# Will this change to a Trainium2 kernel pass its check?

The kernel runs 3 model parts in a row (unet, mamba780, pythia1b) on the 8 cores of one Trainium2 chip. It is written with Tile and Bass and kept as a source tree under src/, which a build step joins into one file. The check builds it, runs it in the instruction-level simulator with the race detector on, and compares the outputs with a reference. The source before the change passes.

## The change

~~~diff
--- a/src/common/consts.py
+++ b/src/common/consts.py
@@ -44,5 +44,7 @@
     v.tensor_reduce(m["sel4"], m["identf"].rearrange("p (g k) -> p k g", g=4), AX.X, ALU.add).then_inc(s.dve)
     v.wait_ge(s.dve, n.dve + 10)
     v.tensor_copy(m["sel4b"], m["sel4"]).then_inc(s.dve)
-    return n._replace(dve=n.dve + 11, pool=n.pool + 11)
+    v.wait_ge(s.pool, n.pool + 10)
+    v.tensor_copy(m["trib"], m["tri"]).then_inc(s.dve)
+    return n._replace(dve=n.dve + 12, pool=n.pool + 11)
 
--- a/src/common/kit.py
+++ b/src/common/kit.py
@@ -17,9 +17,9 @@
         self.pe, self.act, self.dve, self.pool = (tc.alloc_semaphore(f"{n}_at") for n in ("pe", "act", "dve", "pool"))
         self.par = [tc.alloc_semaphore(f"par{i}") for i in range(5)]
         self.ring = [tc.alloc_semaphore(f"ring{i}") for i in range(RING)]
-        self.sent, self.gone = (tc.alloc_semaphore(n) for n in ("sent", "gone"))
+        self.sent, self.gone, self.settled = (tc.alloc_semaphore(n) for n in ("sent", "gone", "settled"))
         self.recv = [tc.alloc_semaphore(f"recv{i}", fresh=True) for i in range(LANES)]
-        self.credit = [tc.alloc_semaphore(f"credit{i}", fresh=True) for i in range(3)]
+        self.credit = [tc.alloc_semaphore(f"credit{i}", fresh=True) for i in range(4)]
 def whole(tensor):
     return tensor[tuple(slice(None) for _ in tensor.shape)]
 class Kit:
--- a/src/mamba/block.py
+++ b/src/mamba/block.py
@@ -1,22 +1,23 @@
 from src.common import exchange
 from src.mamba import handover, out, prenorm, proj, ssd
-def run(kit, n):
-    m, s, g = kit.m, kit.s, kit.nc.gpsimd
+def project(kit, n):
     xg_at = n.dve + 2
     n = prenorm.run(kit, n)
-    n = proj.run(kit, n, xg_at)
+    return proj.run(kit, n, xg_at)
+def scan(kit, n):
+    m, s, g = kit.m, kit.s, kit.nc.gpsimd
     n = ssd.states(kit, n)
     n = ssd.chunk(kit, n, 0, n.pool)
     n = ssd.values(kit, n, 0)
+    first = n.pool
     n = handover.block(kit, n, 2, (1, 2))
-    n = ssd.chunk(kit, n, 1, n.pool - 2)
+    n = ssd.chunk(kit, n, 1, first)
+    n = out.run(kit, n, 2, 7)
     n = ssd.values(kit, n, 1)
-    for b, banks in ((0, (6, 7)), (1, (3, 4)), (3, (6, 7))):
-        n = handover.block(kit, n, b, banks)
-    g.wait_ge(s.pe, n.pe)
-    exchange.grant(kit, 2, [m["Z2"], m["Z0"], m["Z1"]])
-    n = out.run(kit, n, 2, 0)
-    n = ssd.chunk(kit, n, 2, n.pool - 3)
-    n = out.run(kit, n, 0, 1)
-    return out.run(kit, n, 1, 2)
+    for b in (0, 1, 3):
+        n = handover.block(kit, n, b, (1, 2))
+    g.wait_ge(s.act, n.act)
+    exchange.grant(kit, 3, [m["Z0"], m["Z1"]])
+    exchange.grant(kit, 0, [m["GP"]])
+    return n
 
--- a/src/mamba/config.py
+++ b/src/mamba/config.py
@@ -11,5 +11,5 @@
 }
 GA, GO, TV, TP = 0, 12, 15, 27
 ORDER = (2, 0, 1)
-PG, Z, DT, U, WO, END = 33, 39, 45, 51, 57, 58
+PG, Z, DT, U, WO, END = 34, 40, 46, 52, 58, 59
 
--- a/src/mamba/handover.py
+++ b/src/mamba/handover.py
@@ -2,6 +2,7 @@
 from src.mamba.config import COLS
 def block(kit, n, b, banks):
     nc, m, s = kit.nc, kit.m, kit.s
+    a, g = nc.scalar, nc.gpsimd
     y = m["y0n"][:, b, 0:1280].rearrange("p (r x) -> p r x", x=160)
     nc.tensor.wait_ge(s.act, n.act)
     nc.tensor.wait_ge(s.dve, n.dve)
@@ -13,21 +14,20 @@
             mm = nc.tensor.transpose(out, m["G0"][:, 5 * half + k, 128 * b : 128 * b + 128], m["identb"])
         mm.then_inc(s.pe)
     first, second = (kit.psb(i)[:, 0:640].rearrange("p (t k) -> p t k", k=128) for i in banks)
-    nc.scalar.wait_ge(s.pe, n.pe + 1)
-    nc.scalar.copy(y[:, 0:5, 0:128], first).then_inc(s.act)
-    nc.vector.wait_ge(s.pe, n.pe + 2)
-    nc.vector.tensor_copy(y[:, 5:8, 0:128], second[:, 0:3]).then_inc(s.dve)
-    for a in range(2):
-        nc.vector.tensor_copy(y[:, :, 128 + 16 * a : 144 + 16 * a], second[:, 3 + a].rearrange("p (r k) -> p r k", r=8)).then_inc(s.dve)
-    g = nc.gpsimd
-    g.wait_ge(s.act, n.act + 1)
-    g.wait_ge(s.dve, n.dve + 3)
+    a.wait_ge(s.pe, n.pe + 1)
+    a.copy(y[:, 0:5, 0:128], first).then_inc(s.act)
+    a.wait_ge(s.pe, n.pe + 2)
+    a.copy(y[:, 5:8, 0:128], second[:, 0:3]).then_inc(s.act)
+    for i in range(2):
+        a.copy(y[:, :, 128 + 16 * i : 144 + 16 * i], second[:, 3 + i].rearrange("p (r k) -> p r k", r=8)).then_inc(s.act)
+    n = n._replace(pe=n.pe + 2, act=n.act + 4)
     if b == 3:
-        return n._replace(pe=n.pe + 2, act=n.act + 1, dve=n.dve + 3)
+        return n
+    g.wait_ge(s.act, n.act)
     g.tensor_copy(m["y0n"][:, b, 1280:1536], m["y0n"][:, b, 0:256]).then_inc(s.pool)
     g.wait_ge(s.pool, n.pool + 1)
     g.tensor_copy(m["xres"][:, b], m["y0n"][:, b, bass.ds(kit.core["gpsimd"] * COLS, COLS)]).then_inc(s.pool)
-    return n._replace(pe=n.pe + 2, act=n.act + 1, dve=n.dve + 3, pool=n.pool + 2)
+    return n._replace(pool=n.pool + 2)
 def store(kit):
     out = kit.outs[0].rearrange("(b p) c -> p b c", p=128)
     kit.nc.sync.dma_start(out=out, in_=kit.m["y0n"][:, :, 0:1280])
--- a/src/mamba/out.py
+++ b/src/mamba/out.py
@@ -27,7 +27,7 @@
     v.wait_ge(s.pool, n.pool + 1)
     v.wait_ge(s.pe, n.pe + 1)
     v.scalar_tensor_tensor(m["yo"][:, b], ps, r[:, 1:2], m["xres"][:, b], ALU.mult, ALU.add).then_inc(s.dve)
-    g.wait_ge(s.credit[2], 32)
+    g.wait_ge(*((s.credit[2], 32) if b == 2 else (s.credit[3], 16)))
     g.wait_ge(s.dve, n.dve + 3)
     exchange.send(kit, ZLANE[b], m[f"Z{b}"], m["yo"][:, b])
     return n._replace(pe=n.pe + 1, dve=n.dve + 3, pool=n.pool + 1, sent=n.sent + 16)
--- a/src/mamba/plan.py
+++ b/src/mamba/plan.py
@@ -1,59 +1,62 @@
-from src.common.arena import BF16, F32, M_OUT, M_PRE, M_PROJ, M_SSD, P_LN, U_AT, U_IN, U_O
+from src.common.arena import BF16, F32, M_OUT, M_PRE, M_PROJ, M_SSD, P_AT, P_END, U_IN, U_O
 D = 168064
 S = 5120
 V = 69824
+C = 209312
 ROWS = [
     ("mz", 51200, (128, 12, 392), BF16, U_IN, M_PROJ),
     ("mu", 60608, (128, 12, 384), BF16, U_IN, M_PROJ),
     ("mpg", V, (128, 12, 256), BF16, U_IN, M_PROJ),
     ("mwo", 76928, (128, 24, 192), BF16, U_IN, M_OUT),
     ("G0", 30720, (128, 10, 512), BF16, U_O, M_SSD),
-    ("y0n", D, (128, 4, 1536), BF16, M_SSD, M_OUT),
+    ("y0n", D, (128, 4, 1536), BF16, M_SSD, P_END),
     ("xg", D + 12288, (128, 12, 384), BF16, M_PRE, M_PROJ),
     ("up", D + 21504, (128, 5, 388), BF16, M_PROJ, M_PROJ),
-    ("uS", D + 25408, (128, 5, 384), BF16, M_PROJ, M_SSD),
-    ("sz", D + 29248, (128, 3, 384), BF16, M_PROJ, M_SSD),
+    ("uS", D + 25408, (128, 5, 384), BF16, M_PROJ, P_AT),
+    ("sz", D + 29248, (128, 3, 384), BF16, M_PROJ, P_AT),
     ("rbc", D + 31552, (128, 384), F32, M_PRE, M_PROJ),
-    ("t1", D + 33088, (128, 384), F32, M_SSD, M_SSD),
-    ("yb", D + 34624, (128, 384), BF16, M_SSD, M_SSD),
+    ("t1", D + 33088, (128, 384), F32, M_SSD, P_AT),
+    ("yb", D + 34624, (128, 384), BF16, M_SSD, P_AT),
     ("sqb", 40960, (128, 10, 384), BF16, M_PRE, M_PRE),
     ("dup", D, (128, 384), BF16, M_PRE, M_PRE),
     ("dg", 0, (128, 20, 128), BF16, M_PRE, M_PROJ),
     ("mrows", 50560, (128, 128), BF16, U_IN, M_PRE),
-    ("pm", S, (128, 36), F32, M_PRE, M_SSD),
+    ("pm", S, (128, 36), F32, M_PRE, P_AT),
     ("rst", S + 160, (128, 3), F32, M_PRE, M_PROJ),
-    ("mrs", S + 192, (128, 3, 2), F32, M_OUT, M_OUT),
+    ("mrs", S + 192, (128, 3, 2), F32, M_OUT, P_AT),
     ("dtb", 50816, (128, 6), BF16, U_IN, M_PROJ),
     ("alog", 50848, (128, 6), BF16, U_IN, M_PROJ),
-    ("skp", 50880, (128, 6), BF16, U_IN, M_SSD),
+    ("skp", 50880, (128, 6), BF16, U_IN, P_AT),
     ("aneg", S + 320, (128, 6), F32, M_PRE, M_PROJ),
     ("wts", S + 352, (128, 10), BF16, M_PRE, M_PRE),
     ("dx", S + 384, (128, 3, 6), F32, M_PROJ, M_PROJ),
     ("dl", S + 480, (128, 3, 6), F32, M_PROJ, M_PROJ),
-    ("dt", S + 576, (128, 3, 6), F32, M_PROJ, M_SSD),
+    ("dt", S + 576, (128, 3, 6), F32, M_PROJ, P_AT),
     ("dA", S + 672, (128, 3, 6), F32, M_PROJ, M_SSD),
     ("lr", S + 768, (128, 3, 6), F32, M_PROJ, M_SSD),
-    ("nlr", S + 864, (128, 3, 6), F32, M_PROJ, M_SSD),
-    ("elr", S + 960, (128, 3, 6), F32, M_PROJ, M_SSD),
+    ("nlr", S + 864, (128, 3, 6), F32, M_PROJ, P_AT),
+    ("elr", S + 960, (128, 3, 6), F32, M_PROJ, P_AT),
     ("dte", S + 1056, (128, 3, 6), F32, M_PROJ, M_SSD),
-    ("ec", S + 1152, (128, 3, 6), F32, M_PROJ, M_SSD),
-    ("vT", S + 1312, (128, 3, 384), BF16, M_PROJ, M_SSD),
-    ("vdt", S + 3616, (128, 3, 384), BF16, M_PROJ, M_SSD),
-    ("vs", S + 5920, (128, 3, 384), BF16, M_PROJ, M_SSD),
-    ("fd", S + 8224, (128, 6, 128), BF16, M_PROJ, M_SSD),
-    ("lk", 47136, (128, 2, 6, 128), BF16, M_PROJ, M_SSD),
+    ("ec", S + 1152, (128, 3, 6), F32, M_PROJ, P_AT),
+    ("dAb", C, (128, 2, 18), BF16, M_PROJ, P_AT),
+    ("trib", C + 96, (128, 128), BF16, U_IN, P_AT),
+    ("vT", S + 1312, (128, 3, 384), BF16, M_PROJ, P_AT),
+    ("vdt", S + 3616, (128, 3, 384), BF16, M_PROJ, P_AT),
+    ("vs", S + 5920, (128, 3, 384), BF16, M_PROJ, P_AT),
+    ("fd", S + 8224, (128, 6, 128), BF16, M_PROJ, P_AT),
+    ("lk", 47136, (128, 2, 6, 128), BF16, M_PROJ, P_AT),
     ("vde", V, (128, 2, 384), BF16, M_SSD, M_SSD),
     ("pn", V + 1536, (128, 2, 128), BF16, M_SSD, M_SSD),
-    ("gT", V + 2048, (128, 3, 128), BF16, M_SSD, M_SSD),
-    ("H", V + 2816, (128, 2, 384), BF16, M_SSD, M_SSD),
-    ("ys", V + 4352, (128, 3, 400), BF16, M_SSD, M_SSD),
+    ("gT", V + 2048, (128, 3, 128), BF16, M_SSD, P_AT),
+    ("H", V + 2816, (128, 2, 384), BF16, M_SSD, P_AT),
+    ("ys", V + 4352, (128, 3, 400), BF16, M_SSD, P_AT),
     ("Y2", 40960, (128, 8, 386), BF16, M_PROJ, M_OUT),
-    ("Y0", D + 12288, (128, 8, 386), BF16, M_SSD, M_OUT),
-    ("Y1", 60608, (128, 8, 386), BF16, M_SSD, M_OUT),
-    ("xres", 66784, (128, 3, 192), BF16, M_SSD, M_OUT),
-    ("yo", 67936, (128, 3, 192), BF16, M_SSD, M_OUT),
-    ("Z2", 27648, (128, 8, 192), BF16, M_OUT, P_LN),
-    ("Z0", 30720, (128, 8, 192), BF16, M_OUT, P_LN),
-    ("Z1", 0, (128, 8, 192), BF16, M_OUT, P_LN),
+    ("Y0", D + 12288, (128, 8, 386), BF16, M_SSD, P_AT),
+    ("Y1", D + 18464, (128, 8, 386), BF16, M_SSD, P_AT),
+    ("xres", C + 352, (128, 3, 192), BF16, M_SSD, P_AT),
+    ("yo", C + 1504, (128, 3, 192), BF16, M_SSD, P_AT),
+    ("Z2", 27648, (128, 8, 192), BF16, M_OUT, P_END),
+    ("Z0", 30720, (128, 8, 192), BF16, M_OUT, P_END),
+    ("Z1", 0, (128, 8, 192), BF16, M_OUT, P_END),
 ]
 
--- a/src/mamba/proj.py
+++ b/src/mamba/proj.py
@@ -2,7 +2,7 @@
 from src.common.kit import ACT, ALU
 from src.mamba import prenorm
 from src.mamba.config import DT, PG, U, Z
-PE_END, ACT_END, DVE_END, POOL_END = 22, 26, 29, 3
+PE_END, ACT_END, DVE_END, POOL_END = 22, 26, 32, 3
 Z_PE, Z_ACT, Z_DVE = {2: 4, 0: 6, 1: 8}, {2: 3, 0: 5, 1: 6}, {2: 2, 0: 4, 1: 5}
 Z_BANK = {2: 2, 0: 3, 1: 4}
 def weights(kit, first):
@@ -35,7 +35,9 @@
     for i, bank in enumerate(banks):
         for h in range(3):
             ps = kit.ps[bank][:, 128 * h : 128 * h + 128]
-            nc.tensor.matmul(ps, m["dA"][:, b, 3 * i + h : 3 * i + h + 1].to_broadcast([128, 128]), m["tri"], start=True, stop=False)
+            for half in range(2):
+                col = 6 * b + 3 * i + h
+                nc.tensor.matmul(ps, m["dAb"][:, half, col : col + 1].to_broadcast([128, 128]), m["trib"], start=half == 0, stop=False)
             mm = nc.tensor.matmul(ps, m["identb"], m["fence"], start=False, stop=True)
         mm.then_inc(kit.s.pe)
 def run_pe(kit, n, xg_at):
@@ -65,22 +67,23 @@
         mm = pe.matmul(kit.ps[7][:, part], m["uS"][:, 3, part], m["uS"][:, 4, part], start=True, stop=True)
     mm.then_inc(s.pe)
     turn(kit, 5, 3, (0, 1))
+    tile(kit, 1, m["mu"], 128)
     dve(7)
     flat = m["dA"].rearrange("p b h -> p (b h)")
     pe.matmul(kit.ps[6][:, 0:18], m["tri"], flat, start=True, stop=True)
     pe.matmul(kit.ps[6][:, 32:50], m["onesf"][:, 0:1].to_broadcast([128, 128]), flat, start=True, stop=True).then_inc(s.pe)
-    tile(kit, 1, m["mu"], 128)
     dve(8)
     act(3)
     conv(kit, 2, 0)
     act(6)
+    dve(11)
     decays(kit, (3, 4), 2)
     tile(kit, 0, m["mu"], 256)
     dve(12)
     conv(kit, 1, 1)
     act(21)
     turn(kit, 2, 0, (0, 1, 2))
-    dve(20)
+    dve(23)
     act(11)
     conv(kit, 5, 2)
     act(22)
@@ -98,7 +101,7 @@
         dve(Z_DVE[b])
         a.activation(m["sz"][:, b], kit.ps[Z_BANK[b]][:, 0:384], ACT.Silu, scale=m["rst"][:, b : b + 1]).then_inc(s.act)
     def by_position(group, bank, k):
-        dve(23 + 3 * k)
+        dve(26 + 3 * k)
         a.copy(m["vT"][:, :, 128 * k : 128 * k + 128], kit.psb(bank)[:, 0:384].rearrange("p (b c) -> p b c", b=3)).then_inc(s.act)
     silu_conv(5, 5, 3)
     silu_gate(2)
@@ -116,7 +119,7 @@
     pe(11)
     a.copy(m["pn"].rearrange("p b c -> p (b c)"), kit.psb(5)[:, 0:256]).then_inc(s.act)
     flat = lambda name: m[name].rearrange("p b h -> p (b h)")
-    dve(11)
+    dve(15)
     a.activation(flat("ec"), kit.ps[6][:, 32:50], ACT.Exp).then_inc(s.act)
     a.activation(flat("elr"), flat("lr"), ACT.Exp).then_inc(s.act)
     a.activation(flat("dte"), flat("dte"), ACT.Exp).then_inc(s.act)
@@ -167,23 +170,30 @@
     v.tensor_tensor(m["dA"], m["dt"], m["aneg"].unsqueeze(1).to_broadcast([128, 3, 6]), ALU.mult).then_inc(s.dve)
     scaled(9, 0, 0)
     flat = lambda name: m[name].rearrange("p b h -> p (b h)")
-    pe(12)
+    v.wait_ge(s.dve, n.dve + 7)
+    v.tensor_copy(m["dAb"][:, 0], flat("dA")).then_inc(s.dve)
+    v.wait_ge(s.dve, n.dve + 9)
+    v.tensor_tensor(flat("dx"), flat("dA"), m["dAb"][:, 0], ALU.subtract).then_inc(s.dve)
+    v.wait_ge(s.dve, n.dve + 10)
+    v.tensor_copy(m["dAb"][:, 1], flat("dx")).then_inc(s.dve)
+    scaled(12, 1, 1)
+    pe(13)
     v.tensor_copy(flat("lr"), kit.ps[6][:, 0:18]).then_inc(s.dve)
     v.tensor_scalar_mul(flat("nlr"), kit.ps[6][:, 0:18], -1.0).then_inc(s.dve)
-    v.wait_ge(s.dve, n.dve + 9)
+    v.wait_ge(s.dve, n.dve + 13)
     v.tensor_tensor(flat("dte"), kit.ps[6][:, 32:50], flat("lr"), ALU.subtract).then_inc(s.dve)
-    scaled(13, 1, 1)
     act(14)
     v.tensor_tensor(m["dte"], m["dte"], m["dt"], ALU.mult).then_inc(s.dve)
     links(kit, 2, 0, n.act + 14)
     scaled(17, 0, 2)
-    v.wait_ge(s.dve, n.dve + 13)
+    v.wait_ge(s.dve, n.dve + 16)
     factors(0, 2, 19)
     factors(1, 1, 21)
     factors(2, 5, 22)
 def run_pool(kit, n):
-    kit.nc.gpsimd.wait_ge(kit.s.pe, n.pe + 17)
+    kit.nc.gpsimd.wait_ge(kit.s.pe, n.pe + 20)
     exchange.grant(kit, 1, [kit.m["Y2"], kit.m["Y0"], kit.m["Y1"]])
+    exchange.grant(kit, 2, [kit.m["Z2"]])
     for k in range(3):
         kit.nc.gpsimd.wait_ge(kit.s.act, n.act + (23, 25, 26)[k])
         skip(kit, 2, slice(128 * k, 128 * k + 128), 2 * k, 2)
--- a/src/mamba/ssd.py
+++ b/src/mamba/ssd.py
@@ -4,7 +4,7 @@
 from src.mamba import proj
 from src.mamba.config import GO, ORDER
 LANE = {2: 3, 0: 4, 1: 2}
-INSIDE, BEFORE, DECAY, TURNED = (0, 5, 0), (3, None, 3), (None, (1, 2), (1, 2)), (4, 4, 6)
+INSIDE, BEFORE, DECAY, TURNED = (0, 5, 0), (3, None, 3), (None, (1, 2), (1, 2)), (4, 4, 7)
 def wide(col):
     return col.unsqueeze(2).to_broadcast([128, 6, 64])
 def heads(ap):
--- a/src/pythia/block.py
+++ b/src/pythia/block.py
@@ -1,20 +1,26 @@
+from src.mamba import out, ssd
 from src.pythia import attn, ffn, final, norm
-def run(kit, n):
+def project(kit, n):
     ready = n.dve + 24
     n = norm.run(kit, n)
     n = attn.project(kit, n, ready)
-    qkv = n
-    n = ffn.up(kit, n, ready + 16)
+    return ffn.up(kit, n, ready + 16), n
+def attend(kit, n, qkv, values):
     up = n
     n = attn.combine(kit, n, qkv.act, qkv.dve)
-    n = attn.scores(kit, n, n.dve)
+    combined = n.dve
+    n = ssd.chunk(kit, n, 2, values)
+    n = attn.scores(kit, n, combined)
     n = attn.turn(kit, n)
     n = ffn.hidden(kit, n, up.act, up.dve)
     hid = n.act - 1
     n = attn.softmax(kit, n)
+    n = out.run(kit, n, 0, 0)
     ffn.down(kit, hid)
     n = attn.weighted(kit, n)
     n = attn.values(kit, n, n.dve)
-    n = ffn.attended(kit, n, n.dve)
+    mixed = n.dve
+    n = out.run(kit, n, 1, 0)
+    n = ffn.attended(kit, n, mixed)
     return final.run(kit, n)
 
--- a/src/pythia/config.py
+++ b/src/pythia/config.py
@@ -17,5 +17,5 @@
 }
 PARAMS = (("g_a", 16), ("b_a", 16), ("g_m", 16), ("b_m", 16), ("b_o", 16), ("b_down", 16), ("b_up", 8))
 GA, BA, GM, BM, BO, BD, BU = 0, 16, 32, 48, 64, 80, 96
-K, V, QKV, UP, OUT, DOWN, END = 32, 58, 59, 62, 66, 67, 70
+K, V, QKV, UP, OUT, DOWN, END = 32, 33, 59, 62, 66, 67, 71
 
--- a/src/pythia/ffn.py
+++ b/src/pythia/ffn.py
@@ -39,10 +39,10 @@
     return mm
 def down(kit, act):
     pe, m, s = kit.nc.tensor, kit.m, kit.s
-    for load in range(DOWN, DOWN + 3):
+    for load in range(DOWN, DOWN + 4):
         pe.wait_ge(s.ring[load % 8], 16 * (load // 8 + 1))
     pe.wait_ge(s.act, act)
-    rows = [m["pdA"][:, 0], m["pdA"][:, 1], m["pdB"][:, 0]] + [m["pdC"][:, k] for k in range(5)]
+    rows = [m[name][:, k] for name, count in (("pdA", 2), ("pdB", 1), ("pdC", 2), ("pdD", 3)) for k in range(count)]
     for k in range(8):
         product(kit, k, m["hid"][:, k], rows[k], k in (6, 7))
 def attended(kit, n, dve):
--- a/src/pythia/norm.py
+++ b/src/pythia/norm.py
@@ -36,6 +36,7 @@
     v.bn_aggr(st[:, 24:26], st[:, 0:24]).then_inc(s.dve)
     v.wait_ge(s.dve, n.dve + 5)
     v.tensor_scalar_add(st[:, 26:27], st[:, 25:26], EPS).then_inc(s.dve)
+    nc.gpsimd.wait_ge(s.pool, n.pool)
     nc.gpsimd.wait_ge(s.dve, n.dve + 6)
     nc.gpsimd.tensor_tensor(st[:, 27:28], st[:, 26:27], m["mhalf"][R], ALU.pow).then_inc(s.pool)
     rows = kit.ps[4][:, 0:64].rearrange("p (i k) -> p i k", i=2)
--- a/src/pythia/plan.py
+++ b/src/pythia/plan.py
@@ -10,33 +10,34 @@
     ("pwo", 86144, (128, 2, 2048), BF16, M_SSD, P_FF),
     ("pdB", 94336, (128, 1, 2048), BF16, M_SSD, P_FF),
     ("pdA", 51200, (128, 2, 2048), BF16, M_SSD, P_FF),
-    ("pdC", 180352, (128, 5, 2048), BF16, P_LN, P_FF),
+    ("pdC", 60608, (128, 2, 2048), BF16, M_SSD, P_FF),
+    ("pdD", 110720, (128, 3, 2048), BF16, P_AT, P_FF),
     ("prows", C, (128, 128), BF16, U_IN, P_LN),
     ("brow", C + 256, (1, 768), BF16, U_IN, P_QKV),
     ("cs", C + 1792, (128, 2, 32), BF16, U_IN, P_QKV),
     ("pp", C + 1920, (128, 112), F32, U_O, P_END),
     ("xh", 3072, (128, 12, 32), F32, P_LN, P_LN),
-    ("xs", 4608, (128, 12, 32), BF16, P_LN, P_END),
-    ("hA", 5376, (128, 16, 32), BF16, P_LN, P_QKV),
-    ("hM", 6400, (128, 16, 32), BF16, P_LN, P_FF),
-    ("qT", 7424, (128, 2, 32), BF16, P_QKV, P_AT),
-    ("qkvT", 7552, (128, 6, 32), F32, P_QKV, P_AT),
-    ("sall", 8320, (32, 132), F32, P_QKV, P_AT),
-    ("pr", 8864, (32, 132), F32, P_AT, P_AT),
-    ("pTb", 9408, (128, 32), BF16, P_AT, P_AT),
-    ("mixT", 9472, (128, 2, 32), BF16, P_AT, P_FF),
-    ("sx", 9600, (32, 8), F32, P_AT, P_AT),
-    ("s32", 9632, (128, 32), F32, P_AT, P_AT),
-    ("prod", 9760, (128, 2, 32), F32, P_QKV, P_AT),
-    ("lst", 10016, (128, 32), F32, P_LN, P_LN),
-    ("dsb", 10144, (128, 2048), BF16, P_FF, P_FF),
-    ("qkvp", T, (128, 3, 256), BF16, P_QKV, P_QKV),
-    ("rt", T + 1536, (128, 4, 2, 32), F32, P_QKV, P_QKV),
-    ("upS", T + 2560, (128, 1024), BF16, P_FF, P_FF),
-    ("pre", T + 4608, (128, 8, 32), F32, P_FF, P_FF),
-    ("hid", T + 5632, (128, 8, 32), BF16, P_FF, P_FF),
-    ("part", T + 6144, (128, 16, 24), BF16, P_END, P_END),
-    ("fin", T + 6912, (128, 16, 24), BF16, P_END, P_END),
+    ("xs", 192704, (128, 12, 32), BF16, P_LN, P_END),
+    ("hA", 68800, (128, 16, 32), BF16, P_LN, P_QKV),
+    ("hM", 69824, (128, 16, 32), BF16, P_LN, P_FF),
+    ("lst", 211968, (128, 32), F32, P_LN, P_LN),
+    ("qkvp", 199616, (128, 3, 256), BF16, P_QKV, P_QKV),
+    ("rt", 59392, (128, 4, 2, 32), F32, P_QKV, P_QKV),
+    ("qT", 4608, (128, 2, 32), BF16, P_QKV, P_AT),
+    ("s32", 4736, (128, 32), F32, P_QKV, P_AT),
+    ("prod", 4864, (128, 2, 32), F32, P_QKV, P_AT),
+    ("qkvT", 39936, (128, 6, 32), F32, P_QKV, P_AT),
+    ("pTb", 40704, (128, 32), BF16, P_AT, P_AT),
+    ("mixT", 40768, (128, 2, 32), BF16, P_AT, P_FF),
+    ("sx", 40896, (32, 8), F32, P_AT, P_AT),
+    ("sall", 70848, (32, 132), F32, P_AT, P_AT),
+    ("pr", 68800, (32, 132), F32, P_AT, P_AT),
+    ("upS", T, (128, 1024), BF16, P_QKV, P_FF),
+    ("dsb", T + 2048, (128, 2048), BF16, P_FF, P_FF),
+    ("pre", 3072, (128, 8, 32), F32, P_AT, P_FF),
+    ("hid", 4096, (128, 8, 32), BF16, P_AT, P_FF),
+    ("part", 59392, (128, 16, 24), BF16, P_END, P_END),
+    ("fin", 3072, (128, 16, 24), BF16, P_END, P_END),
     ("orow", T, (24, 2048), BF16, P_END, P_END),
     ("bsum", C + 2368, (128, 16), F32, U_O, P_END),
     ("GP", 33792, (128, 8, 384), BF16, P_LN, P_END),
--- a/src/pythia/weights.py
+++ b/src/pythia/weights.py
@@ -12,7 +12,7 @@
 def rest(kit, name, at):
     m, ins = kit.m, kit.ins
     down = stream.rows(ins["pythia1b_w_down"])
-    src = {"pwo": stream.rows(ins["pythia1b_w_o"]), "pdA": down[:, 0:2], "pdB": down[:, 2:3], "pdC": down[:, 3:8]}
+    src = {"pwo": stream.rows(ins["pythia1b_w_o"]), "pdA": down[:, 0:2], "pdB": down[:, 2:3], "pdC": down[:, 3:5], "pdD": down[:, 5:8]}
     return stream.issue(kit, at, [(m[name], src[name])])
 PARAM_LOADS = len(PARAMS) + 5
 def parameters(kit):
--- a/src/schedule.py
+++ b/src/schedule.py
@@ -1,6 +1,6 @@
 from src.common import consts, exchange, pe, stream
 from src.common.kit import N
-from src.mamba import block, handover, out, prenorm
+from src.mamba import block, handover, out, prenorm, proj
 from src.mamba import plan as mamba_plan
 from src.mamba import weights as mamba_weights
 from src.pythia import block as pythia_block
@@ -10,6 +10,7 @@
 from src.pythia.config import END, K, OUT, V
 from src.unet import attn, conv, intake, output, weights
 from src.unet import plan as unet_plan
+GRANTS = 8
 ROWS = [*consts.ROWS, *unet_plan.ROWS, *mamba_plan.ROWS, *pythia_plan.ROWS]
 def early_loads(kit):
     recv = kit.s.recv
@@ -18,11 +19,11 @@
     mamba_weights.params(kit)
     stream.hold(kit, recv[2], 64)
     pythia_weights.cache(kit, "pK", K)
+    pythia_weights.cache(kit, "pV", V)
     pythia_weights.parameters(kit)
     stream.hold(kit, recv[2], 112)
     mamba_weights.run(kit)
     stream.hold(kit, recv[5], 48)
-    pythia_weights.cache(kit, "pV", V)
     pythia_weights.first(kit)
 def unet(kit, n):
     n = consts.build(kit, n)
@@ -34,31 +35,45 @@
     n = cache.turn(kit, n, range(3), (2, 6))
     n = output.run(kit, n)
     return cache.turn(kit, n, range(3, 6), (2, 6))
+def settle(kit, n):
+    g, s = kit.nc.gpsimd, kit.s
+    for lane, count in ((6, 64), (5, 64), (7, 16), (0, 128)):
+        g.wait_ge(s.recv[lane], count)
+    g.wait_ge(s.sent, n.sent)
+    g.wait_ge(s.gone, 16 * GRANTS)
+    for i in range(8):
+        g.wait_ge(s.ring[i], 16 * ((END - 1 - i) // 8 + 1))
+    g.sem_inc(s.settled, 1)
 def run(kit):
-    g, s = kit.nc.gpsimd, kit.s
-    with kit.tc.tile_critical(name="all"):
+    s, m, done = kit.s, kit.m, {}
+    with kit.tc.tile_critical(name="all", done=done):
         n = unet(kit, N())
         turned = n.pe
         n = norm.setup(kit, n, 4)
         n = prenorm.setup(kit, n)
         pe.warm(kit, 1, 20)
+        n = block.project(kit, n)
         stream.hold(kit, s.pe, turned)
         at = pythia_weights.rest(kit, "pwo", OUT)
         at = pythia_weights.rest(kit, "pdB", at)
-        n = block.run(kit, n)
-        exchange.grant(kit, 0, [kit.m["GP"]])
-        stream.hold(kit, s.pe, n.pe)
-        at = pythia_weights.rest(kit, "pdA", at)
-        pythia_weights.rest(kit, "pdC", at)
-        n = pythia_block.run(kit, n)
-        for lane, count in ((6, 64), (5, 64), (7, 16), (0, 128)):
-            g.wait_ge(s.recv[lane], count)
-        g.wait_ge(s.sent, n.sent)
-        g.wait_ge(s.gone, 112)
-        for i in range(8):
-            g.wait_ge(s.ring[i], 16 * ((END - 1 - i) // 8 + 1))
+        for name, group in (("pdA", 8), ("pdC", 17)):
+            stream.hold(kit, s.pe, n.pe - proj.PE_END + group)
+            at = pythia_weights.rest(kit, name, at)
+        n = block.scan(kit, n)
+        values = n.pool - 4
+        rows = n
+        n, qkv = pythia_block.project(kit, n)
+        stream.hold(kit, s.pe, qkv.pe)
+        pythia_weights.rest(kit, "pdD", at)
+        n = pythia_block.attend(kit, n, qkv, values)
+        settle(kit, n)
+        done[s.act, rows.act] = [m["y0n"]]
+        done[s.pool, rows.pool] = [m["y0n"]]
+        done[s.act, n.act] = done[s.dve, n.dve] = [m["orow"]]
+        done[s.pool, n.pool] = []
+        done[s.settled, 1] = [ap for name, ap in m.items() if name not in ("y0n", "orow")] + kit.ps
     handover.store(kit)
     for b in range(3):
         out.store(kit, b)
-    kit.nc.sync.dma_start(out=kit.outs[2], in_=kit.m["orow"])
+    kit.nc.sync.dma_start(out=kit.outs[2], in_=m["orow"])
 
--- a/src/unet/conv.py
+++ b/src/unet/conv.py
@@ -85,7 +85,7 @@
     n = groupnorm.moments(kit, n._replace(pe=n.pe + 4, act=n.act + 1, dve=at + 1), 0, 2)
     gain, shift = ((G2, B2), (G3, B3))[rnd - 1]
     n = groupnorm.affine(kit, n, m["pc"][:, gain], m["pc"][:, shift], m["aff"][:, rnd], banks[4], EPS, IDLE[rnd - 1])
-    pe_warm.warm(kit, IDLE[rnd - 1], 14)
+    pe_warm.warm(kit, IDLE[rnd - 1], 16)
     g.wait_ge(s.dve, n.dve)
     share.affine(kit, rnd)
     return n._replace(sent=n.sent + (144 if rnd == 2 else 96))
--- a/src/unet/intake.py
+++ b/src/unet/intake.py
@@ -11,25 +11,24 @@
         v.memset(ap, 0.0).then_inc(s.dve)
     nc.tensor.wait_ge(s.pool, consts.IDENT)
     nc.tensor.wait_ge(s.ring[X], 16)
-    for lo, hi, ps in ((0, 128, main), (128, 160, rem)):
+    for lo, hi, ps in ((128, 160, rem), (0, 128, main)):
         for b in range(4):
             mm = nc.tensor.transpose(ps[:, 128 * b : 128 * b + 128], m["xo"][:, b, lo:hi], m["identb"])
         mm.then_inc(s.pe)
-    for group, dst, ps in ((1, m["hs"][:, 0:512], main), (2, m["hr"], rem)):
+    for group, dst, ps in ((1, m["hr"], rem), (2, m["hs"][:, 0:512], main)):
         a.wait_ge(s.pe, n.pe + group)
         a.copy(dst, ps).then_inc(s.act)
     v.wait_ge(s.dve, n.dve + 1)
     v.wait_ge(s.act, n.act + 1)
+    v.bn_stats(m["bn"][0:32, 1, 0:6], m["hr"]).then_inc(s.dve)
+    v.wait_ge(s.act, n.act + 2)
     v.bn_stats(m["bn"][:, 0, 0:6], m["hs"][:, 0:512]).then_inc(s.dve)
-    v.wait_ge(s.act, n.act + 2)
-    v.bn_stats(m["bn"][0:32, 1, 0:6], m["hr"]).then_inc(s.dve)
-    for count, send in ((1, share.main), (2, share.rem)):
-        g.wait_ge(s.act, n.act + count)
-        for i in range(2):
-            send(kit, 0, i)
-    n = n._replace(pe=n.pe + 2, act=n.act + 2, dve=n.dve + 5, sent=n.sent + 64)
-    n = groupnorm.moments(kit, n, 0, 1)
-    return groupnorm.moments(kit, n, 1, 1)
+    g.wait_ge(s.act, n.act + 2)
+    share.rem(kit, 0, 0)
+    share.main(kit, 0, 0)
+    n = n._replace(pe=n.pe + 2, act=n.act + 2, dve=n.dve + 5, sent=n.sent + 32)
+    n = groupnorm.moments(kit, n, 1, 1)
+    return groupnorm.moments(kit, n, 0, 1)
 def parameters(kit, n):
     nc, m, s = kit.nc, kit.m, kit.s
     v, k = nc.vector, len(PARAMS)
@@ -64,9 +63,11 @@
     n = groupnorm.affine(kit, n, m["pc"][:, G1], m["pc"][:, B1], m["aff"][:, 0], kit.ps[7][:, 256:264], EPS, 1)
     g.wait_ge(s.dve, n.dve)
     share.affine(kit, 0)
+    share.rem(kit, 0, 1)
+    share.main(kit, 0, 1)
     kit.core["gpsimd"] = g.partition_id()
-    n = head_parameters(kit, n._replace(sent=n.sent + 32))
-    pe_warm.warm(kit, 1, 14)
+    n = head_parameters(kit, n._replace(sent=n.sent + 64))
+    pe_warm.warm(kit, 1, 20)
     n = share.normalize(kit, n, 0)
     n = share.silu(kit, n, 0)
     g.wait_ge(s.dve, n.dve)
--- a/src/unet/weights.py
+++ b/src/unet/weights.py
@@ -22,6 +22,8 @@
 def convs(kit):
     begin(kit)
     conv(kit, "c1", C1)
+    for lane in range(3):
+        stream.hold(kit, kit.s.recv[lane], 32)
     conv(kit, "c2", C2)
 def heads(kit, name, at):
     core, loads = kit.core["sync"], []
~~~

## Review

The diff reorders run_pe and run_dve in src/mamba/proj.py, adds the tile dAb and shifts several dve counts, so its sequence of counts needs checking first. This call reads the vector-engine part around the changed hunk: which numbered step does each increment give, who writes dx, dA and dAb, and which waits stand before each read?

~~~text
$ cat -n src/mamba/proj.py | sed -n '126,196p'
126	    by_position(19, 2, 0)
127	    silu_conv(20, 5, 2)
128	    by_position(21, 1, 1)
129	    by_position(22, 5, 2)
130	def fades(kit, n, b, groups, banks):
131	    a, m, s = kit.nc.scalar, kit.m, kit.s
132	    for i in range(2):
133	        a.wait_ge(s.pe, n.pe + groups[i])
134	        for h in range(3):
135	            bias = m["nlr"][:, b, 3 * i + h : 3 * i + h + 1]
136	            a.activation(m["fd"][:, 3 * i + h], kit.ps[banks[i]][:, 128 * h : 128 * h + 128], ACT.Exp, bias=bias).then_inc(s.act)
137	def links(kit, b, slot, act):
138	    v, m, s = kit.nc.vector, kit.m, kit.s
139	    for h in range(6):
140	        v.wait_ge(s.act, act + 1 + h)
141	        v.tensor_tensor(m["lk"][:, slot, h], m["fd"][:, h], m["gT"][:, b], ALU.mult).then_inc(s.dve)
142	def run_dve(kit, n):
143	    nc, m, s = kit.nc, kit.m, kit.s
144	    v = nc.vector
145	    pe, act = (lambda k: v.wait_ge(s.pe, n.pe + k)), (lambda k: v.wait_ge(s.act, n.act + k))
146	    def scaled(group, bank, k):
147	        pe(group)
148	        v.tensor_tensor(m["up"][:, k, 3:387], kit.ps[bank][:, 0:384], m["rbc"], ALU.mult).then_inc(s.dve)
149	    def step(b):
150	        pe(Z_PE[b])
151	        v.scalar_tensor_tensor(m["dx"][:, b], kit.ps[Z_BANK[b]][:, 384:390], m["rst"][:, b : b + 1], m["dtb"], ALU.mult, ALU.add).then_inc(s.dve)
152	    def factors(k, bank, group):
153	        pe(group)
154	        for b, dst, f in ((0, m["vde"][:, 0], "dte"), (1, m["vde"][:, 1], "dte"), (2, m["vdt"][:, 2], "dt")):
155	            out = dst[:, 128 * k : 128 * k + 128].rearrange("p (h e) -> p h e", h=2)
156	            val = kit.psb(bank)[:, 128 * b : 128 * b + 128].rearrange("p (h e) -> p h e", h=2)
157	            v.tensor_tensor(out, val, m[f][:, b, 2 * k : 2 * k + 2].unsqueeze(2).to_broadcast([128, 2, 64]), ALU.mult).then_inc(s.dve)
158	    act(1)
159	    scaled(1, 0, 3)
160	    step(2)
161	    scaled(3, 1, 4)
162	    step(0)
163	    step(1)
164	    act(9)
165	    v.scalar_tensor_tensor(m["dt"], m["dx"], 0.0, m["dl"], ALU.max, ALU.add).then_inc(s.dve)
166	    v.wait_ge(s.dve, n.dve + 6)
167	    v.tensor_tensor(m["dA"], m["dt"], m["aneg"].unsqueeze(1).to_broadcast([128, 3, 6]), ALU.mult).then_inc(s.dve)
168	    scaled(9, 0, 0)
169	    flat = lambda name: m[name].rearrange("p b h -> p (b h)")
170	    pe(12)
171	    v.tensor_copy(flat("lr"), kit.ps[6][:, 0:18]).then_inc(s.dve)
172	    v.tensor_scalar_mul(flat("nlr"), kit.ps[6][:, 0:18], -1.0).then_inc(s.dve)
173	    v.wait_ge(s.dve, n.dve + 9)
174	    v.tensor_tensor(flat("dte"), kit.ps[6][:, 32:50], flat("lr"), ALU.subtract).then_inc(s.dve)
175	    scaled(13, 1, 1)
176	    act(14)
177	    v.tensor_tensor(m["dte"], m["dte"], m["dt"], ALU.mult).then_inc(s.dve)
178	    links(kit, 2, 0, n.act + 14)
179	    scaled(17, 0, 2)
180	    v.wait_ge(s.dve, n.dve + 13)
181	    factors(0, 2, 19)
182	    factors(1, 1, 21)
183	    factors(2, 5, 22)
184	def run_pool(kit, n):
185	    kit.nc.gpsimd.wait_ge(kit.s.pe, n.pe + 17)
186	    exchange.grant(kit, 1, [kit.m["Y2"], kit.m["Y0"], kit.m["Y1"]])
187	    for k in range(3):
188	        kit.nc.gpsimd.wait_ge(kit.s.act, n.act + (23, 25, 26)[k])
189	        skip(kit, 2, slice(128 * k, 128 * k + 128), 2 * k, 2)
190	def skip(kit, b, cols, head, count):
191	    m, f = kit.m, kit.m["skp"][:, head : head + count].unsqueeze(2).to_broadcast([128, count, 64])
192	    heads = lambda ap: ap.rearrange("p (h e) -> p h e", h=count)
193	    kit.nc.gpsimd.tensor_tensor(heads(m["vs"][:, b, cols]), heads(m["vT"][:, b, cols]), f, ALU.mult).then_inc(kit.s.pool)
194	def run(kit, n, xg_at):
195	    run_pe(kit, n, xg_at)
196	    run_act(kit, n)
~~~

The increments now read: dA is 7, dAb 9 and 11, dx 10, scaled bank 1 is 12, lr 13, dte 15 and 16, links 17 to 22, factors 24 to 32, matching DVE_END 32; dx is rewritten after act 9. From the tensor hunk in the diff: which group numbers do tile, turn, conv and decays give, which waits guard banks 0 to 7, and who on the scalar engine reads dx?

~~~text
$ cat -n src/mamba/proj.py | sed -n '1,80p'
1	from src.common import exchange
2	from src.common.kit import ACT, ALU
3	from src.mamba import prenorm
4	from src.mamba.config import DT, PG, U, Z
5	PE_END, ACT_END, DVE_END, POOL_END = 22, 26, 29, 3
6	Z_PE, Z_ACT, Z_DVE = {2: 4, 0: 6, 1: 8}, {2: 3, 0: 5, 1: 6}, {2: 2, 0: 4, 1: 5}
7	Z_BANK = {2: 2, 0: 3, 1: 4}
8	def weights(kit, first):
9	    for load in range(first, first + 6):
10	        kit.nc.tensor.wait_ge(kit.s.ring[load % 8], 16 * (load // 8 + 1))
11	def tile(kit, bank, w, lo, xg_at=None):
12	    nc, m, s = kit.nc, kit.m, kit.s
13	    for t in range(12):
14	        if xg_at is not None:
15	            nc.tensor.wait_ge(s.dve, xg_at + t)
16	        mm = nc.tensor.matmul(kit.ps[bank][:, 0:384], w[:, t, lo : lo + 128], m["xg"][:, t], start=t == 0, stop=t == 11)
17	    mm.then_inc(s.pe)
18	def gate(kit, b):
19	    nc, m = kit.nc, kit.m
20	    for t in range(12):
21	        mm = nc.tensor.matmul(kit.ps[Z_BANK[b]][:, 0:390], m["xg"][:, t, 128 * b : 128 * b + 128], m["mz"][:, t, 0:390], start=t == 0, stop=t == 11)
22	    mm.then_inc(kit.s.pe)
23	def conv(kit, bank, k):
24	    nc, m = kit.nc, kit.m
25	    for j in range(4):
26	        mm = nc.tensor.matmul(kit.ps[bank][:, 0:384], m["dg"][:, 4 * k + j], m["up"][:, k, j : j + 384], start=j == 0, stop=j == 3)
27	    mm.then_inc(kit.s.pe)
28	def turn(kit, bank, k, chunks):
29	    nc, m = kit.nc, kit.m
30	    for i, b in enumerate(chunks):
31	        mm = nc.tensor.transpose(kit.psb(bank)[:, 128 * i : 128 * i + 128], m["uS"][:, k, 128 * b : 128 * b + 128], m["identb"])
32	    mm.then_inc(kit.s.pe)
33	def decays(kit, banks, b):
34	    nc, m = kit.nc, kit.m
35	    for i, bank in enumerate(banks):
36	        for h in range(3):
37	            ps = kit.ps[bank][:, 128 * h : 128 * h + 128]
38	            nc.tensor.matmul(ps, m["dA"][:, b, 3 * i + h : 3 * i + h + 1].to_broadcast([128, 128]), m["tri"], start=True, stop=False)
39	            mm = nc.tensor.matmul(ps, m["identb"], m["fence"], start=False, stop=True)
40	        mm.then_inc(kit.s.pe)
41	def run_pe(kit, n, xg_at):
42	    nc, m, s = kit.nc, kit.m, kit.s
43	    pe = nc.tensor
44	    act, dve = (lambda k: pe.wait_ge(s.act, n.act + k)), (lambda k: pe.wait_ge(s.dve, n.dve + k))
45	    weights(kit, PG)
46	    act(0)
47	    tile(kit, 0, m["mpg"], 0, xg_at)
48	    prenorm.row(kit, n._replace(pe=n.pe + 1))
49	    tile(kit, 1, m["mpg"], 128)
50	    weights(kit, Z)
51	    weights(kit, DT)
52	    gate(kit, 2)
53	    dve(1)
54	    conv(kit, 5, 3)
55	    gate(kit, 0)
56	    dve(3)
57	    act(1)
58	    conv(kit, 6, 4)
59	    gate(kit, 1)
60	    weights(kit, U)
61	    tile(kit, 0, m["mu"], 0)
62	    act(4)
63	    for b in range(3):
64	        part = slice(128 * b, 128 * b + 128)
65	        mm = pe.matmul(kit.ps[7][:, part], m["uS"][:, 3, part], m["uS"][:, 4, part], start=True, stop=True)
66	    mm.then_inc(s.pe)
67	    turn(kit, 5, 3, (0, 1))
68	    dve(7)
69	    flat = m["dA"].rearrange("p b h -> p (b h)")
70	    pe.matmul(kit.ps[6][:, 0:18], m["tri"], flat, start=True, stop=True)
71	    pe.matmul(kit.ps[6][:, 32:50], m["onesf"][:, 0:1].to_broadcast([128, 128]), flat, start=True, stop=True).then_inc(s.pe)
72	    tile(kit, 1, m["mu"], 128)
73	    dve(8)
74	    act(3)
75	    conv(kit, 2, 0)
76	    act(6)
77	    decays(kit, (3, 4), 2)
78	    tile(kit, 0, m["mu"], 256)
79	    dve(12)
80	    conv(kit, 1, 1)
~~~

Groups now: tile bank 1 is 12, dA product 13, conv 14, decays 15 and 16, tile bank 0 is 17, conv 18, then turn and conv 20, so the moved tile still follows dve 3, the last reader of bank 1. Scalar readers of dx were not shown; they remain to be read. From the plan hunks: where does the shared pythia plan place its rows against offsets 209312 to 212096?

~~~text
$ cat -n src/pythia/plan.py | sed -n '1,50p'
1	from src.common.arena import BF16, F32, M_SSD, P_AT, P_END, P_FF, P_LN, P_QKV, U_IN, U_O
2	C = 206848
3	T = 40960
4	ROWS = [
5	    ("pK", 86144, (128, 24, 256), BF16, U_IN, U_O),
6	    ("pV", 98432, (128, 24, 256), BF16, U_IN, P_AT),
7	    ("pqkv", 110720, (128, 16, 768), BF16, U_IN, P_QKV),
8	    ("pup", 135296, (128, 16, 1024), BF16, U_IN, P_FF),
9	    ("KT", 15360, (128, 24, 2, 128), BF16, U_O, P_AT),
10	    ("pwo", 86144, (128, 2, 2048), BF16, M_SSD, P_FF),
11	    ("pdB", 94336, (128, 1, 2048), BF16, M_SSD, P_FF),
12	    ("pdA", 51200, (128, 2, 2048), BF16, M_SSD, P_FF),
13	    ("pdC", 180352, (128, 5, 2048), BF16, P_LN, P_FF),
14	    ("prows", C, (128, 128), BF16, U_IN, P_LN),
15	    ("brow", C + 256, (1, 768), BF16, U_IN, P_QKV),
16	    ("cs", C + 1792, (128, 2, 32), BF16, U_IN, P_QKV),
17	    ("pp", C + 1920, (128, 112), F32, U_O, P_END),
18	    ("xh", 3072, (128, 12, 32), F32, P_LN, P_LN),
19	    ("xs", 4608, (128, 12, 32), BF16, P_LN, P_END),
20	    ("hA", 5376, (128, 16, 32), BF16, P_LN, P_QKV),
21	    ("hM", 6400, (128, 16, 32), BF16, P_LN, P_FF),
22	    ("qT", 7424, (128, 2, 32), BF16, P_QKV, P_AT),
23	    ("qkvT", 7552, (128, 6, 32), F32, P_QKV, P_AT),
24	    ("sall", 8320, (32, 132), F32, P_QKV, P_AT),
25	    ("pr", 8864, (32, 132), F32, P_AT, P_AT),
26	    ("pTb", 9408, (128, 32), BF16, P_AT, P_AT),
27	    ("mixT", 9472, (128, 2, 32), BF16, P_AT, P_FF),
28	    ("sx", 9600, (32, 8), F32, P_AT, P_AT),
29	    ("s32", 9632, (128, 32), F32, P_AT, P_AT),
30	    ("prod", 9760, (128, 2, 32), F32, P_QKV, P_AT),
31	    ("lst", 10016, (128, 32), F32, P_LN, P_LN),
32	    ("dsb", 10144, (128, 2048), BF16, P_FF, P_FF),
33	    ("qkvp", T, (128, 3, 256), BF16, P_QKV, P_QKV),
34	    ("rt", T + 1536, (128, 4, 2, 32), F32, P_QKV, P_QKV),
35	    ("upS", T + 2560, (128, 1024), BF16, P_FF, P_FF),
36	    ("pre", T + 4608, (128, 8, 32), F32, P_FF, P_FF),
37	    ("hid", T + 5632, (128, 8, 32), BF16, P_FF, P_FF),
38	    ("part", T + 6144, (128, 16, 24), BF16, P_END, P_END),
39	    ("fin", T + 6912, (128, 16, 24), BF16, P_END, P_END),
40	    ("orow", T, (24, 2048), BF16, P_END, P_END),
41	    ("bsum", C + 2368, (128, 16), F32, U_O, P_END),
42	    ("GP", 33792, (128, 8, 384), BF16, P_LN, P_END),
43	]
~~~

Scalar readers of dx were left out by the cut listing. From the diff's run_act hunk: which scalar step reads dx and writes dl, which vector waits stand before fades and before the exponentials of ec, elr and dte, and does conv of group 20 follow every reader of up?

~~~text
$ cat -n src/mamba/proj.py | sed -n '78,129p'
78	    tile(kit, 0, m["mu"], 256)
79	    dve(12)
80	    conv(kit, 1, 1)
81	    act(21)
82	    turn(kit, 2, 0, (0, 1, 2))
83	    dve(20)
84	    act(11)
85	    conv(kit, 5, 2)
86	    act(22)
87	    turn(kit, 1, 1, (0, 1, 2))
88	    act(24)
89	    turn(kit, 5, 2, (0, 1, 2))
90	def run_act(kit, n):
91	    nc, m, s = kit.nc, kit.m, kit.s
92	    a = nc.scalar
93	    pe, dve = (lambda k: a.wait_ge(s.pe, n.pe + k)), (lambda k: a.wait_ge(s.dve, n.dve + k))
94	    def silu_conv(group, bank, k):
95	        pe(group)
96	        a.activation(m["uS"][:, k], kit.ps[bank][:, 0:384], ACT.Silu).then_inc(s.act)
97	    def silu_gate(b):
98	        dve(Z_DVE[b])
99	        a.activation(m["sz"][:, b], kit.ps[Z_BANK[b]][:, 0:384], ACT.Silu, scale=m["rst"][:, b : b + 1]).then_inc(s.act)
100	    def by_position(group, bank, k):
101	        dve(23 + 3 * k)
102	        a.copy(m["vT"][:, :, 128 * k : 128 * k + 128], kit.psb(bank)[:, 0:384].rearrange("p (b c) -> p b c", b=3)).then_inc(s.act)
103	    silu_conv(5, 5, 3)
104	    silu_gate(2)
105	    silu_conv(7, 6, 4)
106	    silu_gate(0)
107	    silu_gate(1)
108	    dve(5)
109	    a.activation(m["dl"], m["dx"], ACT.Abs).then_inc(s.act)
110	    a.wait_ge(s.act, n.act + 7)
111	    a.activation(m["dl"], m["dl"], ACT.Exp, scale=-1.0).then_inc(s.act)
112	    a.wait_ge(s.act, n.act + 8)
113	    a.activation(m["dl"], m["dl"], ACT.Ln, bias=1.0).then_inc(s.act)
114	    pe(10)
115	    a.copy(m["gT"].rearrange("p b t -> p (b t)"), kit.ps[7][:, 0:384]).then_inc(s.act)
116	    pe(11)
117	    a.copy(m["pn"].rearrange("p b c -> p (b c)"), kit.psb(5)[:, 0:256]).then_inc(s.act)
118	    flat = lambda name: m[name].rearrange("p b h -> p (b h)")
119	    dve(11)
120	    a.activation(flat("ec"), kit.ps[6][:, 32:50], ACT.Exp).then_inc(s.act)
121	    a.activation(flat("elr"), flat("lr"), ACT.Exp).then_inc(s.act)
122	    a.activation(flat("dte"), flat("dte"), ACT.Exp).then_inc(s.act)
123	    fades(kit, n, 2, (15, 16), (3, 4))
124	    silu_conv(14, 2, 0)
125	    silu_conv(18, 1, 1)
126	    by_position(19, 2, 0)
127	    silu_conv(20, 5, 2)
128	    by_position(21, 1, 1)
129	    by_position(22, 5, 2)
~~~

The placements of the other rows are still unknown. The diff's schedule hunk joins consts, unet, mamba and pythia rows, and plan imports phase names from src/common/arena.py. What order do the phase names have, and which rows of src/unet carry an offset, a dtype and two phases?

~~~text
$ grep -rnE '^    \("[A-Za-z0-9]+", .*(BF16|F32), [A-Z_]+[0-9]*, [A-Z_]+[0-9]*\)|^[A-Z_, 0-9]+ = range|^(D|S|V|C|T|LIMIT) = ' src/unet
src/unet/config.py:4:G1, B1, G2, B2, G3, B3 = range(6)
src/unet/config.py:15:BQ, BK, BV = range(3)
src/unet/plan.py:2:D = 168064
src/unet/plan.py:5:    ("c1", 0, (128, 30, 160), BF16, U_IN, U_C1),
src/unet/plan.py:6:    ("c2", 9600, (128, 30, 160), BF16, U_IN, U_C2),
src/unet/plan.py:7:    ("G", 19200, (128, 10, 512), BF16, U_IN, U_QKV),
src/unet/plan.py:8:    ("wq", 30720, (128, 10, 256), BF16, U_IN, U_QKV),
src/unet/plan.py:9:    ("wk", 35840, (128, 10, 256), BF16, U_IN, U_QKV),
src/unet/plan.py:10:    ("wv", 40960, (128, 10, 256), BF16, U_IN, U_QKV),
src/unet/plan.py:11:    ("wo", 46080, (128, 10, 160), BF16, U_IN, U_O),
src/unet/plan.py:12:    ("xo", 49280, (128, 4, 160), BF16, U_IN, U_C2),
src/unet/plan.py:13:    ("hp", D, (128, 10, 516), BF16, U_IN, U_QKV),
src/unet/plan.py:14:    ("Gm", D + 10336, (128, 8, 640), BF16, U_QKV, U_O),
src/unet/plan.py:15:    ("hs", 29440, (128, 640), BF16, U_IN, U_O),
src/unet/plan.py:16:    ("hr", D + 21824, (32, 512), BF16, U_IN, U_O),
src/unet/plan.py:17:    ("hx", D + 22848, (128, 10, 128), BF16, U_QKV, U_QKV),
src/unet/plan.py:18:    ("x2", E + 864, (128, 512), F32, U_C2, U_O),
src/unet/plan.py:19:    ("x2r", E + 2912, (32, 512), F32, U_C2, U_O),
src/unet/plan.py:20:    ("rp", E + 4960, (128, 512), F32, U_C1, U_O),
src/unet/plan.py:21:    ("urow", E + 7008, (6, 160), BF16, U_IN, U_IN),
src/unet/plan.py:22:    ("crow1", E + 7328, (2, 160), BF16, U_IN, U_C1),
src/unet/plan.py:23:    ("crow2", E + 7648, (1, 160), BF16, U_IN, U_C2),
src/unet/plan.py:25:    ("hrow", E + 8288, (30, 128), BF16, U_IN, U_IN),
src/unet/plan.py:26:    ("pc", E + 8544, (128, 6, 2), F32, U_IN, U_C2),
src/unet/plan.py:27:    ("ph", E + 8608, (128, 30), F32, U_IN, U_IN),
src/unet/plan.py:28:    ("po", E + 8736, (128, 3, 2), F32, U_IN, U_AT),
src/unet/plan.py:29:    ("bn", E + 8768, (128, 2, 12), F32, U_IN, U_C2),
src/unet/plan.py:30:    ("mv", E + 8864, (128, 2, 3), F32, U_IN, U_C2),
src/unet/plan.py:31:    ("gs", E + 8896, (4, 4), F32, U_IN, U_C2),
src/unet/plan.py:32:    ("aff", E + 8928, (128, 3, 2, 2), F32, U_IN, U_C2),
src/unet/plan.py:33:    ("AF", E + 8992, (128, 3, 10, 2), F32, U_IN, U_QKV),
src/unet/plan.py:34:    ("q", 0, (128, 640), BF16, U_QKV, U_AT),
src/unet/plan.py:35:    ("km", 1280, (128, 2, 512), BF16, U_QKV, U_AT),
src/unet/plan.py:36:    ("va", 3328, (128, 4, 256), BF16, U_QKV, U_AT),
src/unet/plan.py:37:    ("p", 5376, (128, 4, 512), BF16, U_AT, U_AT),
src/unet/plan.py:38:    ("pT", 9472, (128, 4, 512), BF16, U_AT, U_AT),
src/unet/plan.py:39:    ("mixn", 13568, (128, 5, 128), BF16, U_AT, U_O),
src/unet/plan.py:40:    ("smax", 14848, (128, 40), F32, U_AT, U_AT),
~~~

In src/mamba/proj.py, dx has one scalar reader, Abs at line 109, finished before act 9, and conv group 20 is the last read of up, so no hazard stays there. pp and bsum end at 209280, below 209312; phase order was not shown. Open: PSUM banks and counts of the moved chunk 2. From the ssd hunk: which banks, tiles and waits does chunk use?

~~~text
$ cat -n src/mamba/ssd.py | sed -n '1,80p'
1	from src.common import exchange
2	from src.common.arena import F32
3	from src.common.kit import ACT, ALU
4	from src.mamba import proj
5	from src.mamba.config import GO, ORDER
6	LANE = {2: 3, 0: 4, 1: 2}
7	INSIDE, BEFORE, DECAY, TURNED = (0, 5, 0), (3, None, 3), (None, (1, 2), (1, 2)), (4, 4, 6)
8	def wide(col):
9	    return col.unsqueeze(2).to_broadcast([128, 6, 64])
10	def heads(ap):
11	    return ap.rearrange("p (h e) -> p h e", h=6)
12	def states(kit, n):
13	    nc, m, s = kit.nc, kit.m, kit.s
14	    v = nc.vector
15	    nc.tensor.wait_ge(s.act, n.act)
16	    nc.tensor.wait_ge(s.dve, n.dve)
17	    for b in range(2):
18	        mm = nc.tensor.matmul(kit.ps[6 + b][:, 0:384], m["pn"][:, b], m["vde"][:, b], start=True, stop=True)
19	    mm.then_inc(s.pe)
20	    v.wait_ge(s.pe, n.pe + 1)
21	    v.tensor_tensor(heads(m["t1"]), heads(kit.ps[6][:, 0:384]), wide(m["ec"][:, 1]), ALU.mult).then_inc(s.dve)
22	    v.wait_ge(s.dve, n.dve + 1)
23	    v.tensor_tensor(m["H"][:, 1], m["t1"], kit.ps[7][:, 0:384], ALU.add).then_inc(s.dve)
24	    nc.scalar.wait_ge(s.dve, n.dve + 1)
25	    nc.scalar.copy(m["H"][:, 0], kit.ps[6][:, 0:384]).then_inc(s.act)
26	    return n._replace(pe=n.pe + 1, act=n.act + 1, dve=n.dve + 2)
27	def values(kit, n, b):
28	    g, m, s = kit.nc.gpsimd, kit.m, kit.s
29	    g.tensor_tensor(heads(m["vdt"][:, b]), heads(m["vT"][:, b]), wide(m["dt"][:, b]), ALU.mult).then_inc(s.pool)
30	    proj.skip(kit, b, slice(0, 384), 0, 6)
31	    return n._replace(pool=n.pool + 2)
32	def quadratic(kit, n, i, values_at, links_at):
33	    nc, m, s = kit.nc, kit.m, kit.s
34	    pe, b = nc.tensor, ORDER[i]
35	    inside = kit.ps[INSIDE[i]][:, 0:384]
36	    pe.wait_ge(s.pool, values_at)
37	    pe.wait_ge(s.dve, links_at)
38	    pe.matmul(inside, m["identb"], m["vs"][:, b], start=True, stop=False)
39	    for h in range(6):
40	        part = slice(64 * h, 64 * h + 64)
41	        mm = pe.matmul(inside[:, part], m["lk"][:, i % 2, h], m["vdt"][:, b, part], start=False, stop=h == 5)
42	    mm.then_inc(s.pe)
43	    if b:
44	        pe.matmul(kit.ps[BEFORE[i]][:, 0:384], m["uS"][:, 4, 128 * b : 128 * b + 128], m["H"][:, b - 1], start=True, stop=True).then_inc(s.pe)
45	def gated(kit, n, i, groups):
46	    v, m, s = kit.nc.vector, kit.m, kit.s
47	    b = ORDER[i]
48	    inside = kit.ps[INSIDE[i]][:, 0:384]
49	    v.wait_ge(s.pe, groups[-1])
50	    if b:
51	        v.tensor_tensor(heads(m["t1"]), heads(kit.ps[BEFORE[i]][:, 0:384]), wide(m["elr"][:, b]), ALU.mult).then_inc(s.dve)
52	        v.wait_ge(s.dve, n.dve + 1)
53	        v.tensor_tensor(m["t1"], m["t1"], inside, ALU.add).then_inc(s.dve)
54	        v.wait_ge(s.dve, n.dve + 2)
55	        v.tensor_tensor(m["yb"], m["t1"], m["sz"][:, b], ALU.mult).then_inc(s.dve)
56	    else:
57	        v.tensor_tensor(m["yb"], inside, m["sz"][:, b], ALU.mult).then_inc(s.dve)
58	    return n._replace(dve=n.dve + (3 if b else 1))
59	def chunk(kit, n, i, values_at):
60	    nc, m, s = kit.nc, kit.m, kit.s
61	    pe, v, g, b = nc.tensor, nc.vector, nc.gpsimd, ORDER[i]
62	    if i:
63	        pe.wait_ge(s.act, n.act)
64	        pe.wait_ge(s.dve, n.dve)
65	        proj.decays(kit, DECAY[i], b)
66	        kit.nc.scalar.wait_ge(s.dve, n.dve)
67	        proj.fades(kit, n, b, (1, 2), DECAY[i])
68	        proj.links(kit, b, i % 2, n.act)
69	        n = n._replace(pe=n.pe + 2, act=n.act + 6, dve=n.dve + 6)
70	    quadratic(kit, n, i, values_at, n.dve)
71	    groups = [n.pe + 1, n.pe + 2] if b else [n.pe + 1]
72	    n = gated(kit, n, i, groups)._replace(pe=groups[-1])
73	    ys = m["ys"][:, i]
74	    nc.scalar.wait_ge(s.dve, n.dve)
75	    nc.scalar.activation(m["t1"], m["yb"], ACT.Square, accum_out=ys[:, 384:386].bitcast(F32)).then_inc(s.act)
76	    pe.wait_ge(s.dve, n.dve)
77	    ps = kit.psb(TURNED[i])
78	    for k in range(3):
79	        mm = pe.transpose(ps[:, 128 * k : 128 * k + 128], m["yb"][:, 128 * k : 128 * k + 128], m["identb"])
80	    mm.then_inc(s.pe)
~~~

Chunk 2 waits on act and dve of n before touching banks 1 and 2, then writes banks 0, 3 and 7, which its decays wait only covers if readers are counted in n. Handovers 0 and 1 each add 2 after values, so pool minus 4 after handovers 0 and 1 is right. From the pythia block hunk: which banks do combine, scores, turn, softmax, weighted and values hold, and which waits precede them?

~~~text
$ cat -n src/pythia/attn.py | sed -n '1,80p'
1	from src.common.kit import ACT, ALU, AX
2	from src.pythia.config import FIRST, QKV, V
3	from src.pythia.weights import PARAM_LOADS
4	def project(kit, n, ready):
5	    nc, m, s = kit.nc, kit.m, kit.s
6	    v, pe = nc.vector, nc.tensor
7	    halves = ((kit.ps[5], 0, 512), (kit.ps[6][:, 0:256], 512, 768))
8	    for load in range(QKV, QKV + 3):
9	        pe.wait_ge(s.ring[load % 8], 16 * (load // 8 + 1))
10	    pe.wait_ge(s.par[4], 16 * PARAM_LOADS)
11	    for t in range(16):
12	        pe.wait_ge(s.dve, ready - 15 + t)
13	        g = slice(32 * (t % 4), 32 * (t % 4) + 32)
14	        for ps, a, b in halves:
15	            pe.matmul(ps[g], m["hA"][:, t], m["pqkv"][:, t, a:b], start=t < 4, stop=t >= 12 and t % 4 != 0)
16	    for ps, a, b in halves:
17	        mm = pe.matmul(ps[0:32], m["ones"][0:1, 0:32], m["brow"][:, a:b], start=False, stop=True)
18	    mm.then_inc(s.pe)
19	    qk = kit.ps[5].rearrange("p (i e) -> p i e", i=2)
20	    lo, hi = qk[:, :, 0:32], qk[:, :, 32:64]
21	    cos, sin = (m["cs"][:, i : i + 1].to_broadcast([128, 2, 32]) for i in range(2))
22	    v.wait_ge(s.pe, n.pe + 1)
23	    for i, (a, b) in enumerate(((lo, cos), (hi, sin), (hi, cos), (lo, sin))):
24	        v.tensor_tensor(m["rt"][:, i], a, b, ALU.mult).then_inc(s.dve)
25	    v.tensor_copy(m["qkvp"][:, 0:2, 64:256], qk[:, :, 64:256]).then_inc(s.dve)
26	    v.wait_ge(s.dve, n.dve + 4)
27	    v.tensor_tensor(m["qkvp"][:, 0:2, 0:32], m["rt"][:, 0], m["rt"][:, 1], ALU.subtract).then_inc(s.dve)
28	    v.tensor_tensor(m["qkvp"][:, 0:2, 32:64], m["rt"][:, 2], m["rt"][:, 3], ALU.add).then_inc(s.dve)
29	    nc.scalar.wait_ge(s.pe, n.pe + 1)
30	    nc.scalar.copy(m["qkvp"][:, 2], kit.ps[6][:, 0:256]).then_inc(s.act)
31	    return n._replace(pe=n.pe + 1, act=n.act + 1, dve=n.dve + 7)
32	def combine(kit, n, act, dve):
33	    nc, m, s = kit.nc, kit.m, kit.s
34	    v = nc.vector
35	    flat, ps = m["qkvp"].rearrange("p k e -> p (k e)"), kit.ps[4][:, 0:192]
36	    nc.tensor.wait_ge(s.act, act)
37	    nc.tensor.wait_ge(s.dve, dve)
38	    for i in range(6):
39	        mm = nc.tensor.matmul(ps[:, 32 * i : 32 * i + 32], flat[:, 128 * i : 128 * i + 128], m["sel4b"], start=True, stop=True)
40	    mm.then_inc(s.pe)
41	    v.wait_ge(s.pe, n.pe + 1)
42	    v.tensor_copy(m["qT"], ps[:, 0:64].rearrange("p (e t) -> p e t", e=2)).then_inc(s.dve)
43	    v.tensor_copy(m["qkvT"].rearrange("p k t -> p (k t)"), ps).then_inc(s.dve)
44	    v.memset(m["s32"], 0.0).then_inc(s.dve)
45	    v.wait_ge(s.dve, n.dve + 2)
46	    v.tensor_tensor(m["prod"], m["qkvT"][:, 0:2], m["qkvT"][:, 2:4], ALU.mult).then_inc(s.dve)
47	    return n._replace(pe=n.pe + 1, dve=n.dve + 4)
48	def scores(kit, n, dve):
49	    nc, m, s = kit.nc, kit.m, kit.s
50	    pe, out = nc.tensor, kit.ps[5][:, 0:32]
51	    pe.wait_ge(s.dve, dve - 3)
52	    for b in range(24):
53	        t = FIRST + b
54	        for e in range(2):
55	            pe.matmul(out[:, t : t + 1], m["KT"][:, b, e], m["qT"][:, e, t : t + 1], start=e == 0, stop=e == 1)
56	    pe.wait_ge(s.dve, dve)
57	    for e in range(2):
58	        mm = pe.matmul(kit.ps[6][0:32, 256:257], m["prod"][:, e], m["onesf"][:, 0:1], start=e == 0, stop=e == 1)
59	    mm.then_inc(s.pe)
60	    return n._replace(pe=n.pe + 1)
61	def turn(kit, n):
62	    nc, m, s = kit.nc, kit.m, kit.s
63	    v = nc.vector
64	    v.wait_ge(s.pe, n.pe)
65	    v.tensor_copy(m["s32"][:, FIRST:], kit.ps[5][:, FIRST:32]).then_inc(s.dve)
66	    nc.tensor.wait_ge(s.dve, n.dve + 1)
67	    nc.tensor.transpose(kit.ps[6][0:32, 0:128], m["s32"], m["identf"]).then_inc(s.pe)
68	    v.wait_ge(s.pe, n.pe + 1)
69	    v.tensor_copy(m["sall"][:, 0:128], kit.ps[6][0:32, 0:128]).then_inc(s.dve)
70	    v.tensor_copy(m["sall"][:, 128:129], kit.ps[6][0:32, 256:257]).then_inc(s.dve)
71	    return n._replace(pe=n.pe + 1, dve=n.dve + 3)
72	def softmax(kit, n):
73	    nc, m, s = kit.nc, kit.m, kit.s
74	    v, sx, p = nc.vector, m["sx"], m["pr"][:, 0:129]
75	    v.wait_ge(s.dve, n.dve)
76	    v.tensor_reduce(sx[:, 0:1], m["sall"][:, 0:129], AX.X, ALU.max, negate=True).then_inc(s.dve)
77	    v.wait_ge(s.dve, n.dve + 1)
78	    v.tensor_scalar_mul(sx[:, 1:2], sx[:, 0:1], 0.0625).then_inc(s.dve)
79	    nc.scalar.wait_ge(s.dve, n.dve + 2)
80	    nc.scalar.activation(p, m["sall"][:, 0:129], ACT.Exp, bias=sx[:, 1:2], scale=0.0625, accum_out=sx[:, 2:3]).then_inc(s.act)
~~~

attn.py lines 1 to 80 place combine in bank 4, scores and the transpose in banks 5 and 6, so chunk 2 with banks 0, 1, 2, 3 and 7 does not meet them; attn.py past line 80 was cut and weighted and values stay open. From the ffn hunk: which banks do up, hidden, down and attended keep, and would out.run with bank 0 before down and before attended fall on one?

~~~text
$ cat -n src/pythia/ffn.py | sed -n '1,70p'
1	from src.common.kit import ACT, ALU
2	from src.pythia.config import BU, DOWN, FIRST, OUT, UP
3	BANKS = (1, 2, 3, 7)
4	def up(kit, n, ready):
5	    nc, m, s = kit.nc, kit.m, kit.s
6	    pe = nc.tensor
7	    for load in range(UP, UP + 4):
8	        pe.wait_ge(s.ring[load % 8], 16 * (load // 8 + 1))
9	    for t in range(16):
10	        pe.wait_ge(s.dve, ready - 15 + t)
11	        g = slice(32 * (t % 4), 32 * (t % 4) + 32)
12	        for i in range(2):
13	            mm = pe.matmul(kit.ps[(3, 7)[i]][g], m["hM"][:, t], m["pup"][:, t, 512 * i : 512 * i + 512], start=t < 4, stop=t >= 12)
14	    mm.then_inc(s.pe)
15	    nc.vector.wait_ge(s.pe, n.pe + 1)
16	    nc.vector.tensor_copy(m["upS"][:, 0:512], kit.ps[3]).then_inc(s.dve)
17	    nc.scalar.wait_ge(s.pe, n.pe + 1)
18	    nc.scalar.copy(m["upS"][:, 512:1024], kit.ps[7]).then_inc(s.act)
19	    return n._replace(pe=n.pe + 1, act=n.act + 1, dve=n.dve + 1)
20	def hidden(kit, n, act, dve):
21	    nc, m, s = kit.nc, kit.m, kit.s
22	    ps = kit.ps[1][:, 0:256]
23	    nc.tensor.wait_ge(s.act, act)
24	    nc.tensor.wait_ge(s.dve, dve)
25	    for k in range(8):
26	        mm = nc.tensor.matmul(ps[:, 32 * k : 32 * k + 32], m["upS"][:, 128 * k : 128 * k + 128], m["sel4b"], start=True, stop=True)
27	    mm.then_inc(s.pe)
28	    bias = m["pp"][:, BU : BU + 8].unsqueeze(2).to_broadcast([128, 8, 32])
29	    nc.vector.wait_ge(s.pe, n.pe + 1)
30	    nc.vector.tensor_tensor(m["pre"], ps.rearrange("p (k t) -> p k t", k=8), bias, ALU.add).then_inc(s.dve)
31	    nc.scalar.wait_ge(s.dve, n.dve + 1)
32	    nc.scalar.activation(m["hid"], m["pre"], ACT.Gelu_apprx_tanh).then_inc(s.act)
33	    nc.scalar.activation(m["sx"][:, 4:5], m["mhalf"][0:32], ACT.Exp).then_inc(s.act)
34	    return n._replace(pe=n.pe + 1, act=n.act + 2, dve=n.dve + 1)
35	def product(kit, i, lhs, rhs, last):
36	    g = slice(32 * (i % 4), 32 * (i % 4) + 32)
37	    for k, bank in enumerate(BANKS):
38	        mm = kit.nc.tensor.matmul(kit.ps[bank][g], lhs, rhs[:, 512 * k : 512 * k + 512], start=i < 4, stop=last)
39	    return mm
40	def down(kit, act):
41	    pe, m, s = kit.nc.tensor, kit.m, kit.s
42	    for load in range(DOWN, DOWN + 3):
43	        pe.wait_ge(s.ring[load % 8], 16 * (load // 8 + 1))
44	    pe.wait_ge(s.act, act)
45	    rows = [m["pdA"][:, 0], m["pdA"][:, 1], m["pdB"][:, 0]] + [m["pdC"][:, k] for k in range(5)]
46	    for k in range(8):
47	        product(kit, k, m["hid"][:, k], rows[k], k in (6, 7))
48	def attended(kit, n, dve):
49	    nc, m, s = kit.nc, kit.m, kit.s
50	    pe = nc.tensor
51	    pe.wait_ge(s.ring[OUT % 8], 16 * (OUT // 8 + 1))
52	    pe.wait_ge(s.dve, dve)
53	    for e in range(2):
54	        mm = product(kit, 8 + e, m["mixT"][:, e], m["pwo"][:, e], True)
55	    mm.then_inc(s.pe)
56	    for k, bank in enumerate(BANKS):
57	        out = m["dsb"][:, 512 * k : 512 * k + 512]
58	        engine = (nc.vector, nc.scalar)[k % 2]
59	        engine.wait_ge(s.pe, n.pe + 1)
60	        (nc.scalar.copy(out, kit.ps[bank]).then_inc(s.act) if k % 2 else nc.vector.tensor_copy(out, kit.ps[bank]).then_inc(s.dve))
61	    for c in range(16):
62	        if c % 4 == 0:
63	            pe.wait_ge(*((s.act, n.act + c // 8 + 1) if c // 4 % 2 else (s.dve, n.dve + c // 8 + 1)))
64	        mm = pe.matmul(kit.ps[4][:, 32 * c : 32 * c + 32], m["dsb"][:, 128 * c : 128 * c + 128], m["sel4b"], start=True, stop=True)
65	    mm.then_inc(s.pe)
66	    nc.vector.wait_ge(s.pe, n.pe + 2)
67	    nc.vector.tensor_copy(m["part"], kit.ps[4].rearrange("p (c t) -> p c t", c=16)[:, :, FIRST:]).then_inc(s.dve)
68	    return n._replace(pe=n.pe + 2, act=n.act + 2, dve=n.dve + 3)
~~~

Hidden's bank 1 and down's banks 1, 2, 3 and 7 follow chunk 2, whose tensor waits on links and gated cover the reads of banks 0 to 3, while the reader of bank 7 was not shown; bank 0 is not in BANKS, so out.run stays apart from down. Still open: credit and receive counts, with the mamba grant on credit 2 now releasing Z2 alone. From the out and grant hunks: who increments or waits on credit, recv and gone?

~~~text
$ grep -rnE 'credit|recv\b|\bgone|grant\(|remote|core_barrier' src
src/mamba/proj.py:186:    exchange.grant(kit, 1, [kit.m["Y2"], kit.m["Y0"], kit.m["Y1"]])
src/mamba/handover.py:9:        nc.tensor.wait_ge(s.recv[6], 48)
src/mamba/block.py:17:    exchange.grant(kit, 2, [m["Z2"], m["Z0"], m["Z1"]])
src/mamba/ssd.py:85:    g.wait_ge(s.credit[1], 32)
src/mamba/out.py:12:    v.wait_ge(s.recv[LANE[b]], GATHERED[b])
src/mamba/out.py:19:    pe.wait_ge(s.recv[LANE[b]], GATHERED[b])
src/mamba/out.py:30:    g.wait_ge(s.credit[2], 32)
src/mamba/prenorm.py:33:        engine.wait_ge(s.recv[5], 48)
src/pythia/norm.py:22:        engine.wait_ge(s.recv[5], 64)
src/pythia/final.py:7:    g.wait_ge(s.credit[0], 48)
src/pythia/final.py:13:    pe.wait_ge(s.recv[0], 128)
src/schedule.py:15:    recv = kit.s.recv
src/schedule.py:19:    stream.hold(kit, recv[2], 64)
src/schedule.py:22:    stream.hold(kit, recv[2], 112)
src/schedule.py:24:    stream.hold(kit, recv[5], 48)
src/schedule.py:49:        exchange.grant(kit, 0, [kit.m["GP"]])
src/schedule.py:55:            g.wait_ge(s.recv[lane], count)
src/schedule.py:57:        g.wait_ge(s.gone, 112)
src/common/kit.py:20:        self.sent, self.gone = (tc.alloc_semaphore(n) for n in ("sent", "gone"))
src/common/kit.py:21:        self.recv = [tc.alloc_semaphore(f"recv{i}", fresh=True) for i in range(LANES)]
src/common/kit.py:22:        self.credit = [tc.alloc_semaphore(f"credit{i}", fresh=True) for i in range(3)]
src/common/exchange.py:1:def grant(kit, which, bufs):
src/common/exchange.py:2:    kit.nc.gpsimd.remote_sem_update_broadcast(kit.s.credit[which], kit.s.gone, release=bufs)
src/common/exchange.py:4:    kit.nc.gpsimd.remote_dma_broadcast_einops(dst, src, remote_sem=kit.s.recv[lane], local_sem=kit.s.sent, repeat=pattern, sizes=sizes or None)
src/unet/intake.py:73:    exchange.grant(kit, 0, [m["G"]])
src/unet/output.py:9:    pe.wait_ge(s.recv[2], 128)
src/unet/output.py:10:    pe.wait_ge(s.recv[3], 16)
src/unet/output.py:24:    pe.wait_ge(s.recv[4], 16)
src/unet/output.py:41:    g.wait_ge(s.credit[2], 16)
src/unet/attn.py:155:    exchange.grant(kit, 1, [m["Gm"]])
src/unet/attn.py:159:    exchange.grant(kit, 2, [m["G0"]])
src/unet/attn.py:160:    g.wait_ge(s.credit[1], 16)
src/unet/conv.py:72:    g.wait_ge(s.credit[0], 16 * rnd)
src/unet/conv.py:97:    exchange.grant(kit, 0, [kit.m["G"]])
src/unet/share.py:30:    v.wait_ge(s.recv[2], COUNT[rnd])
src/unet/share.py:32:        v.wait_ge(s.recv[i], COUNT[rnd])
~~~

credit 2 gets one unet grant and the new Z2 grant, credit 3 one grant, gone eight; counts of 32 and 16 fit those. The c2 hold waits for recv 0 to 2, so parameters loaded behind it on the same queue would block. From unet/weights and out: in which order are loads and holds issued, who waits on par, and what are ZLANE, E and constants' offsets?

~~~text
$ grep -rnE 'stream\.hold|s\.par\[|ZLANE.*=|dma_start|unet_weights|weights\.(convs|heads|params|begin|parameters)|    (convs|parameters|params|begin|heads)\(|^E = |^[A-Z] = [0-9]{4}|\("(tri|ones|onesf|fence|mhalf|identb|sel4b)", [0-9A-Z]|U_IN,.*range|GATHERED =' src
src/mamba/handover.py:33:    kit.nc.sync.dma_start(out=out, in_=kit.m["y0n"][:, :, 0:1280])
src/mamba/plan.py:2:D = 168064
src/mamba/plan.py:3:S = 5120
src/mamba/plan.py:4:V = 69824
src/mamba/weights.py:40:        nc.sync.dma_start(out=dst, in_=src).then_inc(kit.s.par[2], 16)
src/mamba/out.py:6:GATHERED = {2: 32, 0: 32, 1: 144}
src/mamba/out.py:7:ZLANE = {2: 5, 0: 6, 1: 7}
src/mamba/out.py:35:    kit.nc.sync.dma_start(out=kit.outs[1][128 * b : 128 * b + 128], in_=kit.m[f"Z{b}"].rearrange("p r c -> p (r c)"))
src/mamba/prenorm.py:8:    nc.tensor.wait_ge(s.par[2], 16 * PARAM_LOADS)
src/mamba/prenorm.py:12:    nc.scalar.wait_ge(s.par[2], 16 * PARAM_LOADS)
src/mamba/prenorm.py:35:        a.dma_start(out=m["dup"][96 + 16 * i : 112 + 16 * i], in_=x[0:16, 8 + i]).then_inc(s.par[3], 16)
src/mamba/prenorm.py:41:            v.wait_ge(s.par[3], 32)
src/pythia/norm.py:8:    nc.tensor.wait_ge(s.par[4], 16 * PARAM_LOADS)
src/pythia/attn.py:10:    pe.wait_ge(s.par[4], 16 * PARAM_LOADS)
src/pythia/plan.py:2:C = 206848
src/pythia/plan.py:3:T = 40960
src/pythia/weights.py:20:    q, sem, at = nc.sync, kit.s.par[4], 0
src/pythia/weights.py:25:        q.dma_start(out=m["brow"][:, 256 * i : 256 * i + 256], in_=ins["pythia1b_b_" + name].unsqueeze(0)).then_inc(sem, 16)
src/pythia/weights.py:27:        q.dma_start(out=m["cs"][:, i], in_=ins["pythia1b_" + name].rearrange("a k -> (a k)").partition_broadcast(128)).then_inc(sem, 16)
src/schedule.py:16:    weights.convs(kit)
src/schedule.py:18:    mamba_weights.params(kit)
src/schedule.py:19:    stream.hold(kit, recv[2], 64)
src/schedule.py:21:    pythia_weights.parameters(kit)
src/schedule.py:22:    stream.hold(kit, recv[2], 112)
src/schedule.py:24:    stream.hold(kit, recv[5], 48)
src/schedule.py:45:        stream.hold(kit, s.pe, turned)
src/schedule.py:50:        stream.hold(kit, s.pe, n.pe)
src/schedule.py:63:    kit.nc.sync.dma_start(out=kit.outs[2], in_=kit.m["orow"])
src/common/params.py:3:    engine.dma_start(out=rows[first : first + n], in_=vec.rearrange("(t k) -> t k", k=128)).then_inc(sem, 16)
src/common/arena.py:5:(U_IN, U_C1, U_C2, U_QKV, U_AT, U_O, M_PRE, M_PROJ, M_SSD, M_OUT, P_LN, P_QKV, P_AT, P_FF, P_END) = range(15)
src/common/stream.py:10:        q.dma_start(out=dst, in_=src).then_inc(ring[i % RING], 16)
src/common/consts.py:6:    ("identb", OFF + 512, (128, 128), BF16, U_IN, P_END),
src/common/consts.py:7:    ("tri", OFF + 768, (128, 128), F32, U_IN, P_END),
src/common/consts.py:8:    ("fence", OFF + 1280, (128, 128), BF16, U_IN, P_END),
src/common/consts.py:9:    ("ones", OFF + 1536, (128, 128), BF16, U_IN, P_END),
src/common/consts.py:10:    ("onesf", OFF + 1792, (128, 32), F32, U_IN, P_END),
src/common/consts.py:12:    ("sel4b", OFF + 3168, (128, 32), BF16, U_IN, P_END),
src/common/consts.py:13:    ("mhalf", OFF + 2048, (128, 1), F32, U_IN, P_END),
src/common/consts.py:18:FILLS = (("identf", 1.0), ("mhalf", -0.5), ("indm", 1.0 / 40.0), ("indr", 1.0 / 40.0), ("back", 1.0), ("tri", 1.0), ("fence", 0.0), ("ones", 1.0), ("onesf", 1.0))
src/unet/intake.py:36:    nc.tensor.wait_ge(s.par[0], 16 * k)
(48 lines in all)
~~~

ZLANE gives Z2 lane 5, whose count 48 is awaited by prenorm before the Z2 grant; the phase order is shown (arena.py:5), but the 48-line list was cut, so unet holds stay unseen. From consts and the c2 hunk: at which pool count is tri finished, and does begin issue the parameter rows before the c2 hold?

~~~text
$ grep -rnE 'affine_select|FILLS|\.memset\(m\[|IDENT =|IDENT\)|^OFF|params\.|from src.common.params|begin\(|def (convs|build|conv)\(kit|conv\(kit, "|n\.pool \+ (i|k|9|10|11)\b' src
src/mamba/proj.py:23:def conv(kit, bank, k):
src/mamba/prenorm.py:11:    params.turn(kit, m["mrows"][0:35], kit.psb(7)[:, 0:35]).then_inc(s.pe)
src/mamba/prenorm.py:45:    v.memset(m["up"][:, :, 0:3], 0.0).then_inc(s.dve)
src/pythia/norm.py:11:    params.turn(kit, m["prows"][0:104], kit.psb(bank)[:, 0:104]).then_inc(s.pe)
src/pythia/attn.py:44:    v.memset(m["s32"], 0.0).then_inc(s.dve)
src/pythia/attn.py:96:    v.memset(m["mixT"], 0.0).then_inc(s.dve)
src/pythia/weights.py:22:        params.load_rows(kit, q, sem, m["prows"], at, ins["pythia1b_" + name])
src/common/consts.py:3:OFF = 203616
src/common/consts.py:18:FILLS = (("identf", 1.0), ("mhalf", -0.5), ("indm", 1.0 / 40.0), ("indr", 1.0 / 40.0), ("back", 1.0), ("tri", 1.0), ("fence", 0.0), ("ones", 1.0), ("onesf", 1.0))
src/common/consts.py:20:def build(kit, n):
src/common/consts.py:24:        g.affine_select(ap, ap, pattern, op, fill, base=base, channel_multiplier=per_partition).then_inc(s.pool)
src/common/consts.py:25:    for name, value in FILLS:
src/common/consts.py:26:        v.memset(m[name], value).then_inc(s.dve)
src/common/consts.py:47:    return n._replace(dve=n.dve + 11, pool=n.pool + 11)
src/unet/intake.py:12:    nc.tensor.wait_ge(s.pool, consts.IDENT)
src/unet/intake.py:37:    params.turn(kit, m["urow"][:, 0:128], kit.psb(7)[:, 0:k])
src/unet/intake.py:38:    params.turn(kit, m["urow"][:, 128:160], kit.psb(7)[0:32, k : 2 * k]).then_inc(s.pe)
src/unet/intake.py:39:    v.memset(m["pc"], 0.0).then_inc(s.dve)
src/unet/intake.py:50:    params.turn(kit, m["hrow"], kit.psb(7)[:, 0:k]).then_inc(s.pe)
src/unet/weights.py:4:def begin(kit):
src/unet/weights.py:15:def conv(kit, name, at):
src/unet/weights.py:22:def convs(kit):
src/unet/weights.py:23:    begin(kit)
src/unet/weights.py:24:    conv(kit, "c1", C1)
src/unet/weights.py:25:    conv(kit, "c2", C2)
~~~

Constants begin at 203616, sel4b ends at 206848, below 209312, and convs runs begin before c2; lines 5 to 14 of unet/weights.py were not shown, so par loads there stay likely. The pool count of tri was not shown. From consts.py lines 20 to 47, of which the grep printed five: which select finishes tri, and does the wait at pool plus 10 cover it?

~~~text
$ cat -n src/common/consts.py | sed -n '1,48p'
1	from src.common.arena import BF16, F32, P_END, U_C2, U_IN
2	from src.common.kit import ALU, AX
3	OFF = 203616
4	ROWS = [
5	    ("identf", OFF, (128, 128), F32, U_IN, P_END),
6	    ("identb", OFF + 512, (128, 128), BF16, U_IN, P_END),
7	    ("tri", OFF + 768, (128, 128), F32, U_IN, P_END),
8	    ("fence", OFF + 1280, (128, 128), BF16, U_IN, P_END),
9	    ("ones", OFF + 1536, (128, 128), BF16, U_IN, P_END),
10	    ("onesf", OFF + 1792, (128, 32), F32, U_IN, P_END),
11	    ("sel4", OFF + 1920, (128, 32), F32, U_IN, P_END),
12	    ("sel4b", OFF + 3168, (128, 32), BF16, U_IN, P_END),
13	    ("mhalf", OFF + 2048, (128, 1), F32, U_IN, P_END),
14	    ("indm", OFF + 2080, (128, 4), F32, U_IN, U_C2),
15	    ("indr", OFF + 2112, (32, 4), F32, U_IN, U_C2),
16	    ("back", OFF + 2144, (4, 2, 128), F32, U_IN, U_C2),
17	]
18	FILLS = (("identf", 1.0), ("mhalf", -0.5), ("indm", 1.0 / 40.0), ("indr", 1.0 / 40.0), ("back", 1.0), ("tri", 1.0), ("fence", 0.0), ("ones", 1.0), ("onesf", 1.0))
19	IDENT, GROUPS = 2, 9
20	def build(kit, n):
21	    nc, m, s = kit.nc, kit.m, kit.s
22	    v, g = nc.vector, nc.gpsimd
23	    def keep(ap, pattern, base, per_partition, op=ALU.is_ge, fill=0.0):
24	        g.affine_select(ap, ap, pattern, op, fill, base=base, channel_multiplier=per_partition).then_inc(s.pool)
25	    for name, value in FILLS:
26	        v.memset(m[name], value).then_inc(s.dve)
27	    g.wait_ge(s.dve, n.dve + 1)
28	    keep(m["identf"], [[-1, 128]], 0, 1, ALU.is_equal)
29	    g.wait_ge(s.pool, n.pool + 1)
30	    g.tensor_copy(m["identb"], m["identf"]).then_inc(s.pool)
31	    g.wait_ge(s.dve, n.dve + 5)
32	    keep(m["indm"], [[-40, 4]], 0, 1)
33	    keep(m["indr"], [[1, 4]], -3, 0)
34	    keep(m["back"][:, 0], [[1, 128]], 0, -40)
35	    keep(m["back"][:, 1], [[0, 128]], -3, 1)
36	    g.wait_ge(s.pool, n.pool + 6)
37	    keep(m["indm"], [[40, 4]], 39, -1)
38	    keep(m["back"][:, 0], [[-1, 128]], 39, 40)
39	    keep(m["back"][:, 1], [[-1, 128]], 31, 0)
40	    g.wait_ge(s.dve, n.dve + 7)
41	    keep(m["tri"], [[1, 128]], 0, -1)
42	    keep(m["fence"], [[1, 128]], 0, -1, fill=-1e30)
43	    v.wait_ge(s.pool, n.pool + 1)
44	    v.tensor_reduce(m["sel4"], m["identf"].rearrange("p (g k) -> p k g", g=4), AX.X, ALU.add).then_inc(s.dve)
45	    v.wait_ge(s.dve, n.dve + 10)
46	    v.tensor_copy(m["sel4b"], m["sel4"]).then_inc(s.dve)
47	    return n._replace(dve=n.dve + 11, pool=n.pool + 11)
~~~

The lines show that tri is pool increment 10, after identf 1, identb 2, four selects to 6, three to 9, so the new wait covers it and build now ends at dve 12. Open stay tile_critical's done argument, unet/weights.py lines 5 to 14, out.py's body and attn.py from line 81. Does the changed kernel pass its check?

## Verdict

1. The change splits dA into two bf16 halves, moves chunk 2 and two out.run parts into pythia, moves tiles, splits grants and adds done counts.
2. Counts: in proj.py dA is dve 7, dAb 9 and 11, scaled bank 1 is 12, lr 13, dte 15 and 16, links to 22, factors to 32. The new waits match. dx is rewritten after act 9, past Abs at line 109. The moved tile follows dve 3, the read of bank 1.
3. tri is pool 10 (consts.py 41), so trib is ordered.
4. Y1 now lies on up and xg. Their last readers are groups 20 and 17, and the grant waits for 20. The pdA hold at group 8 follows mz, the pdC hold at 17 follows mu.
5. Chunk 2 waits on act and dve of n, and uses banks 0, 1, 2, 3, 7. combine and scores use 4, 5, 6. hidden and down come after its links and gated waits.
6. Credit 2 gets two grants (32), credit 3 one (16), gone eight. Z2 uses lane 5, whose 48 prenorm awaits before the grant.
7. values is pool minus 4, after two handovers of 2.
8. The risk that weighs most is Y1 over up, and it comes out ordered. Still open: tile_critical's done in lib, attn.py past line 80, the out.py body and loads before the c2 hold. Each is likely sound.

Forecast: passes.

## The check

~~~text
tile_stack_unet_mamba780_pythia1b.py: 36 modules, 1820 lines
Relative error of output 0 in the simulator: 3.719e-03
Relative error of output 1 in the simulator: 5.310e-03
Relative error of output 2 in the simulator: 6.141e-03
1 passed
~~~

## What the pass rests on

The run passed with errors below 0.0064, so the changed counts held. The new dAb path in decays rests on one wait on the tensor engine. From the changed src/mamba/proj.py: which lines carry dve(11), dAb and dve(8), does each occur once, and does any other tensor wait between them and decays cover increments 9 and 11?

~~~text
$ grep -rnE '^    (dve|act|pe)\(|dAb|decays\(|^    (conv|tile|turn|gate|fades)\(|scaled\(|def run_' src/mamba/proj.py
33:def decays(kit, banks, b):
40:                nc.tensor.matmul(ps, m["dAb"][:, half, col : col + 1].to_broadcast([128, 128]), m["trib"], start=half == 0, stop=False)
43:def run_pe(kit, n, xg_at):
48:    act(0)
49:    tile(kit, 0, m["mpg"], 0, xg_at)
51:    tile(kit, 1, m["mpg"], 128)
54:    gate(kit, 2)
55:    dve(1)
56:    conv(kit, 5, 3)
57:    gate(kit, 0)
58:    dve(3)
59:    act(1)
60:    conv(kit, 6, 4)
61:    gate(kit, 1)
63:    tile(kit, 0, m["mu"], 0)
64:    act(4)
69:    turn(kit, 5, 3, (0, 1))
70:    tile(kit, 1, m["mu"], 128)
71:    dve(7)
75:    dve(8)
76:    act(3)
77:    conv(kit, 2, 0)
78:    act(6)
79:    dve(11)
80:    decays(kit, (3, 4), 2)
81:    tile(kit, 0, m["mu"], 256)
82:    dve(12)
83:    conv(kit, 1, 1)
84:    act(21)
85:    turn(kit, 2, 0, (0, 1, 2))
86:    dve(23)
87:    act(11)
88:    conv(kit, 5, 2)
89:    act(22)
90:    turn(kit, 1, 1, (0, 1, 2))
91:    act(24)
92:    turn(kit, 5, 2, (0, 1, 2))
93:def run_act(kit, n):
111:    dve(5)
117:    pe(10)
(58 lines in all)
~~~

The lines show dve(11) once, at line 79, directly before decays at line 80, and only dve(8), act(3) and act(6) between the dA product and decays, none of which reaches increments 9 or 11. The patch takes this one wait away. Does the check report a race on dAb, or another failure, when decays for block 2 may start after increment 8?

Line 79 of src/mamba/proj.py, dve(11), orders the vector engine's writes of the two bf16 halves of dAb (increments 9 and 11) before the tensor engine reads them in decays at line 80. Without it the tensor engine has waited on dve 8 at most, plus act 3 and act 6, and none of these follows the writes. The race detector should then name a write of dAb by the vector engine and a read by the tensor engine with no order between them, even if the values happen to arrive in time.

~~~diff
--- a/src/mamba/proj.py
+++ b/src/mamba/proj.py
@@ -76,7 +76,6 @@
     act(3)
     conv(kit, 2, 0)
     act(6)
-    dve(11)
     decays(kit, (3, 4), 2)
     tile(kit, 0, m["mu"], 256)
     dve(12)
~~~

The check fails with a data race, RaceCondition, between the vector write of dAb and the tensor read in decays.

~~~text
tile_stack_unet_mamba780_pythia1b.py: 36 modules, 1819 lines
E   concourse.bass_interp.WorkerRaceCondition: Worker process crashed during simulation: 1 (exit code 1), 2 (exit code 1), 3 (exit code 1), 4 (exit code 1), 5 (exit code 1), 6 (exit code 1), 7 (exit code 1), 8 (exit code 1)
E   Worker 1 raised bass_rust.RaceCondition: Single-core race (core 0)
E   READ(timed_kernel/dAb_176) without proper synchronization with prior op WRITE(timed_kernel/dAb_176) which is DVE instruction #212, but this READ is only synchronized with DVE instructions through #211.
E   Prior Instruction I-1937 : DVE TensorCopy wait:S[dve_at]>=210 out=[dt.bfloat16@timed_kernel/dAb_176_set:[[36, 128], [1, 18]]] in=[dt.float32@timed_kernel/dA_170_set:[[18, 128], [1, 18]]]  update:S[dve_at]++1 layer=timed_kernel
E   Current Instruction I-1822 :  PE Matmult wait:S[act_at]>=60 out=[dt.float32@bank3_set:[[512, 128], [1, 128]]] in=[dt.bfloat16@timed_kernel/trib_177_set:[[128, 128], [1, 128]], dt.bfloat16@timed_kernel/dAb_176_set+12:[[36, 128], [0, 128]]] start_tensor_calc=True stop_tensor_calc=False tile_size=(128, 128) tile_position=(0, 0)  layer=timed_kernel
E   Prior WRITE AP: PhysicalAccessPattern(ap=[[36, 128], [1, 18]], offset=0, dtype=dt.bfloat16, dynamic_ap_info=None, memref='timed_kernel/dAb_176', memsetref='timed_kernel/dAb_176_set', shape_register=None, bass_ap=None)
E   Current READ AP: PhysicalAccessPattern(ap=[[36, 128], [0, 128]], offset=12, dtype=dt.bfloat16, dynamic_ap_info=None, memref='timed_kernel/dAb_176', memsetref='timed_kernel/dAb_176_set', shape_register=None, bass_ap=None)
E   Shadow view of prior WRITE:1609
E   Shadow view of current READ:1614
E   Prior Instruction Traceback:
E     File "test_sim_stack_unet_mamba780_pythia1b.py", line 1161, in test_tile_stack_unet_mamba780_pythia1b
E       _rtest()
E     File "test_sim_stack_unet_mamba780_pythia1b.py", line 867, in test_tile_stack_unet_mamba780_pythia1b
E       _ret = tile_stack_unet_mamba780_pythia1b_kernel(tc, ins, outs)
E     File "src/main.py:10, in tile_stack_unet_mamba780_pythia1b_kernel
E       schedule__run(kit)
E     File "src/schedule.py:55, in schedule__run
E       n = mamba_block__project(kit, n)
E     File "src/mamba/block.py:6, in mamba_block__project
E       return mamba_proj__run(kit, n, xg_at)
E     File "src/mamba/proj.py:206, in mamba_proj__run
E       mamba_proj__run_dve(kit, n)
E     File "src/mamba/proj.py:173, in mamba_proj__run_dve
E       v.tensor_copy(m["dAb"][:, 0], flat("dA")).then_inc(s.dve)
E   Current Instruction Traceback:
E     File "test_sim_stack_unet_mamba780_pythia1b.py", line 1161, in test_tile_stack_unet_mamba780_pythia1b
E       _rtest()
E     File "test_sim_stack_unet_mamba780_pythia1b.py", line 867, in test_tile_stack_unet_mamba780_pythia1b
E       _ret = tile_stack_unet_mamba780_pythia1b_kernel(tc, ins, outs)
E     File "src/main.py:10, in tile_stack_unet_mamba780_pythia1b_kernel
E       schedule__run(kit)
E     File "src/schedule.py:55, in schedule__run
E       n = mamba_block__project(kit, n)
E     File "src/mamba/block.py:6, in mamba_block__project
E       return mamba_proj__run(kit, n, xg_at)
E     File "src/mamba/proj.py:204, in mamba_proj__run
E       mamba_proj__run_pe(kit, n, xg_at)
E     File "src/mamba/proj.py:79, in mamba_proj__run_pe
E       mamba_proj__decays(kit, (3, 4), 2)
E     File "src/mamba/proj.py:40, in mamba_proj__decays
E       nc.tensor.matmul(ps, m["dAb"][:, half, col : col + 1].to_broadcast([128, 128]), m["trib"], start=half == 0, stop=False)
E   caused by RuntimeError: in instruction I-1822: OpDebugInfo(OpDebugInfoData { op_name: None, tensorizer_id: None, filename: Some("tile_stack_unet_mamba780_pythia1b.py"), lineno: Some(370), bass_funcname: Some("mamba_proj__decays"), kernel_name: Some("test_tile_stack_unet_mamba780_pythia1b:timed_kernel"), 
E   (The other workers' errors are in this exception's `raised`, and on stderr.)
1 failed
~~~

## Why

In src/mamba/proj.py the vector engine writes the two halves of dAb at its dve increments 9 and 11, counted from the start of run_dve, and the tensor engine waits on dve(11) before the first decays call reads them. With that wait the check passed. With only that wait removed, worker 1 raised RaceCondition: the tensor read in decays was synchronized through DVE instruction 211, while the named write, the copy to the first half, was 212. The runs do not isolate the second half, the split grants, the shifted tiles, the moved chunk 2 or the done counts.

Here the first decays call held where the tensor engine's waits before it reached the count of the last vector write of its decay input (dA before the change, dAb after), and failed where they stopped short.

Read before the verdict: src/mamba/proj.py:126-196, src/mamba/proj.py:1-80, src/pythia/plan.py:1-50, src/mamba/proj.py:78-129, src/mamba/ssd.py:1-80, src/pythia/attn.py:1-80, src/pythia/ffn.py:1-70, src/common/consts.py:1-48.
